# Will this change to a Trainium2 kernel pass its check?

The kernel runs 3 model parts in a row (sdxl, openelm, qwen317) on the 8 cores of one Trainium2 chip. It is written with Tile and Bass and kept as a source tree under src/, which a build step joins into one file. The check builds it, runs it in the instruction-level simulator with the race detector on, and compares the outputs with a reference. The source before the change passes.

## The change

~~~diff
--- a/src/common/exchange.py
+++ b/src/common/exchange.py
@@ -8,17 +8,21 @@
     for dst, src, kind, pattern, sizes in sends:
         inc += cc.remote_dma_broadcast_einops(dst, src, remote_sem=recv, sizes=sizes or None, **{kind: pattern})
     cc.wait_inc(recv, inc, acquire=acquire, block_collective=block)
-def mark(k, cc, sem, delay):
-    cc.remote_sem_update_broadcast(sem, signals=TO_THE_HBM_SIBLING)
-    cc.wait_inc(sem, 1, block_collective=True)
+def mark(k, delay=1, pair=None):
+    if pair:
+        cc, sem = pair
+        cc.remote_sem_update_broadcast(sem, signals=TO_THE_HBM_SIBLING)
+        cc.wait_inc(sem, 1, block_collective=True)
     with section(k, "mark") as s:
         for _ in range(delay):
             s.pool.wait(s.pool, s.pool.did(s.pool.eng.memset(k.t["mark"][:], 0.0)))
         s.finished(s.pool, "mark")
 @contextmanager
-def around(k, groups, stream=None):
-    received = [ap for _, acquire in groups for ap in acquire]
-    with k.tc.collective(replica_groups=ALL, shared_outs=received, sems=len(groups), stream=stream) as cc:
+def around(k, groups, stream=None, output=None):
+    received = [ap for _, acquire in groups for ap in acquire] + ([output[0][:]] if output else [])
+    with k.tc.collective(replica_groups=ALL, shared_outs=received, sems=len(groups) + bool(output), stream=stream) as cc:
+        if output:
+            to_rank_zero(k, cc, [(cc.sems[-1], *output)])
         left = list(zip(cc.sems, groups))
         def send_next():
             recv, (sends, acquire) = left.pop(0)
@@ -31,12 +35,12 @@
         gather(k, cc, cc.sems[1:], pairs, delay)
         if output:
             to_rank_zero(k, cc, [(cc.sems[0], *output)])
-def gather(k, cc, sems, pairs, delay=0):
+def gather(k, cc, sems, pairs, delay=0, block=True):
     counts = [cc.remote_dma_broadcast_einops(dst, src, remote_sem=recv, repeat="R p f -> S p R f") for recv, (dst, src) in zip(sems, pairs)]
     if delay:
-        mark(k, cc, sems[-1], delay)
+        mark(k, delay, (cc, sems[-1]))
     for recv, count, (dst, _) in zip(sems, counts, pairs):
-        cc.wait_inc(recv, count, acquire=[dst], block_collective=True)
+        cc.wait_inc(recv, count, acquire=[dst], block_collective=block)
 def to_rank_zero(k, cc, sends, own=True):
     for rank, arm in arms(k):
         if rank:
--- a/src/common/fold.py
+++ b/src/common/fold.py
@@ -22,8 +22,7 @@
                                      start=first and i == steps[0], stop=last and i == steps[-1])
         counts.append(pe.did(inst))
     return counts
-PIECES = ((0, 2), (2, 5))
-def layer_norm(s, pair, n, gain, bias, xg, xn, st, small, stage, eps, ahead=None, beside=None):
+def layer_norm(s, pair, n, gain, bias, xg, xn, cuts, st, small, stage, eps, ahead=None, beside=None):
     k, pe, act, dve = s.k, s.pe, s.act, s.dve
     bn, mom, tot = st[:, 0:12].rearrange("p (a b) -> p a b", b=6), st[:, 12:14], st[:, 14:18]
     ahead() if ahead else warm(s, 2, stage)
@@ -52,15 +51,15 @@
     dve.wait(dve, dve.did(dve.eng.scalar_tensor_tensor(out=halves(xg[:]), in0=pair[:, :, 0:320], scalar=tot[:, 0:1], in1=halves(gain), op0=Alu.subtract, op1=Alu.mult)))
     beat(s, dve, stage)
     dve.wait(act, a)
-    pieces = [slice(128 * a, 128 * b) for a, b in PIECES]
+    pieces = [slice(128 * a, 128 * b) for a, b in cuts]
     return [dve.did(dve.eng.scalar_tensor_tensor(out=xn[:, c], in0=xg[:, c], scalar=r, in1=bias[:, c], op0=Alu.mult, op1=Alu.add)) for c in pieces]
-def turn(s, xn, ready, outs, banks):
+def turn(s, xn, ready, cuts, outs, banks):
     pe, done = s.pe, []
-    for (a, b), bank, n, lane, out in zip(PIECES, banks, ready, (s.act, s.dve), outs):
+    for (a, b), bank, n, lane, out in zip(cuts, banks, ready, (s.act, s.dve, s.act), outs):
         ps = bank.bitcast(BF16)[:, 0:128 * (b - a)].rearrange("p (j n) -> p j n", j=b - a)
         pe.wait(*n)
         for j in range(a, b):
             inst = pe.eng.transpose(ps[:, j - a, :], xn[:, 128 * j:128 * j + 128], s.k.t["ident"][:, :])
-        done.append(lane.take(pe, pe.did(inst), out, ps.rearrange("p j (c n) -> p j c n", c=2)))
+        done.append((lane, lane.take(pe, pe.did(inst), out, ps.rearrange("p j (c n) -> p j c n", c=2))))
     return done
 
--- a/src/common/outputs.py
+++ b/src/common/outputs.py
@@ -3,9 +3,10 @@
 def own(s, dst, src):
     s.pool.did(s.pool.eng.tensor_copy(dst[:, 0, :], src[:]))
     s.finished(s.pool, dst, src)
-def store(k, rows, last):
-    for rank, _ in arms(k, mybir.EngineType.SP, mybir.EngineType.Activation):
+def store(k, rows, last=False):
+    queues = (k.sp, k.act) if last else (k.sp,)
+    for rank, _ in arms(k, mybir.EngineType.SP, *[mybir.EngineType.Activation] * last):
         if not rank:
-            for i, (out, src) in enumerate(rows + last):
-                (k.act if i > len(rows) else k.sp).dma_start(out=out, in_=src)
+            for i, (out, src) in enumerate(rows):
+                queues[i % len(queues)].dma_start(out=out, in_=src)
 
--- a/src/common/quarter.py
+++ b/src/common/quarter.py
@@ -14,7 +14,7 @@
     width, t = ps.shape[-1], s.k.t
     ss, r, xb = st[:, 0:1], st[:, 1:2], t["rows_bf"][:, 0:width]
     act.wait(pe, n)
-    warm(s, 2, stage)
+    warm(s, 1, stage)
     squares = act.did(act.eng.activation(t["squares"][:, 0:width], ps, Act.Square, accum_out=ss))
     pe.wait(act, squares)
     act.wait(pe, pe.did(pe.eng.matmul(small[:, 0:1], t["pair4"][:, :], ss, start=True, stop=True)))
@@ -24,7 +24,6 @@
     act.wait(act, act.did(act.eng.activation(r, small[:, 0:1], Act.Ln, scale=1.0 / (4 * width), bias=k.eps[eps])))
     beat(s, act, stage)
     dve.wait(act, act.did(act.eng.activation(r, r, Act.Exp, scale=-0.5)))
-    beat(s, act, stage)
     pe.wait(dve, dve.did(dve.eng.tensor_scalar(out=t["diag"][:], in0=t["ident"][:, :], scalar1=r, scalar2=None, op0=Alu.mult)))
     blocks = width // 128
     v = bank[:, 0:width].rearrange("p (j n) -> p j n", j=blocks)
--- a/src/openelm/attn.py
+++ b/src/openelm/attn.py
@@ -1,7 +1,7 @@
 from src.common.arena import BF16
 from src.common.order import section
 from src.common.softmax import divide, exponentials, minus_max
-from src.common.warm import paced, warm
+from src.common.warm import warm
 from src.openelm.config import KEY_HEADS, TOKENS
 from src.openelm.rows import norm_turn
 def attend(s):
@@ -57,19 +57,20 @@
     return pe.did(project(2))
 def sums(t):
     return t.bank("e_attn", "sums")[:, 0:384]
+def start(s):
+    t = s.k.t
+    s.pe.eng.matmul(sums(t), t["identf"][:, :], t["resid"][:, 0:384], start=True, stop=False)
 def run(k):
     t = k.t
     with section(k, "openelm_attn") as s:
         s.early(s.act, t["ste"][:, 20:21], t["e_P"][:, 0, 0:1])
         s.early(s.dve, t["ste"][:, 16:17])
-        s.pe.eng.matmul(sums(t), t["identf"][:, :], t["resid"][:, 0:384], start=True, stop=False)
         warm(s, 2, "e_attn")
-        paced(s, 2, "e_attn")
         n = attend(s)
         counts = norm_turn(s, sums(t), n, [t["e_hSa"][:], t["e_hSb"][:, 0:4, :], t["e_hSb"][:, 4:8, :]], "openelm_g_m", t.bank("e_attn", "small"), t.bank("e_attn", "rows_turned"), "e_attn")
         s.ready(s.dve, counts[0], t["e_hSa"])
         s.ready(s.dve, counts[2], t["e_hSb"])
-        s.finished(s.pe, *(t[x] for x in ("e_qT", "kvR", "ident", "identf", "pair4", "e_mask", "e_v", "e_P", "e_PT", "e_mT", "e_wo", "resid", "rows_bf", "diag", "ste")), *k.pair)
+        s.finished(s.pe, *(t[x] for x in ("e_qT", "kvR", "ident", "pair4", "e_mask", "e_v", "e_P", "e_PT", "e_mT", "e_wo", "rows_bf", "diag", "ste")), *k.pair)
         s.finished(s.act, *(t[x] for x in ("e_P", "ste", "e_PT", "e_mT", "squares", "epsc")), *k.pair)
         s.finished(s.dve, *(t[x] for x in ("e_v", "e_P", "e_PT", "e_mT", "rows_bf", "diag", "ident", "ste", "vecs1", "resid")), *k.pair)
 
--- a/src/openelm/ffn.py
+++ b/src/openelm/ffn.py
@@ -1,10 +1,11 @@
 from src.common.banks import Banks
-from src.common.exchange import all_gather, around, pieces_to_owners
+from src.common.exchange import around, pieces_to_owners
 from src.common.kernel import Act
 from src.common.matmul import gated, partial_sums
 from src.common.order import section
 from src.common.warm import paced, warm
 from src.openelm.config import KT, ROWS, SENT, TOKENS
+from src.qwen317 import rows as intake
 def up(s, banks):
     t, last, first = s.k.t, len(ROWS) - 1, SENT[0]
     pieces_ = [t[f"e_hR{c}"][:].rearrange("p r (i m t) -> p i m r t", i=n, m=2) for c, n in zip("ab", SENT)]
@@ -34,30 +35,29 @@
     t = k.t
     with section(k, "openelm_ffn") as s:
         s.act.eng.preload_act_table(Act.Silu)
-        warm(s, 6, "e_ffn")
-        paced(s, 6, "e_ffn")
+        intake.start(s)
+        warm(s, 3, "e_ffn")
+        paced(s, 5, "e_ffn")
         s.dve.did(s.dve.eng.memset(t["e_hid"][64:128, len(ROWS) - 1, :], 0.0))
         banks = Banks(s, "e_ffn")
         ready = up(s, banks)
         partial_sums(s, banks, lambda a, m: t["e_hid"][:, a, 128 * m:128 * m + 128], lambda a: t["e_wdn"][:, a, :], range(len(ROWS)), ready,
                      pieces(t), (s.act, s.dve, s.act))
-        s.finished(s.pe, "ident", "e_hRa", "e_hRb", "e_wg", "e_wu", "e_wdn", "e_hid")
+        s.finished(s.pe, "ident", "identf", "resid", "e_hRa", "e_hRb", "e_wg", "e_wu", "e_wdn", "e_hid")
         s.finished(s.act, "e_sil", *k.pair)
         s.finished(s.dve, "e_sil", "e_hid", *k.pair)
-def gather(k):
-    all_gather(k, [(k.t["e_hR" + x][:], k.t["e_hS" + x][:].rearrange("p k n -> p (k n)")) for x in "ab"])
+def rows(k):
+    return [(k.t["e_hR" + x][:], k.t["e_hS" + x][:].rearrange("p k n -> p (k n)")) for x in "ab"]
 def exchange(k):
     t = k.t
-    return around(k, pieces_to_owners([(t["e_rsRa"], [(0, t["e_rsS0"])]), (t["e_rsRb"], [(0, t["e_rsS1a"]), (768, t["e_rsS1b"])])]), stream="sums")
-class Total:
-    def __init__(self, s):
-        t = s.k.t
-        self.s, self.p = s, t.bank("q_intake", "sums")[:, 0:384]
-        s.pe.eng.matmul(self.p, t["identf"][:, :], t["resid"][:, 0:384], start=True, stop=False)
-    def take(self):
-        t, pe = self.s.k.t, self.s.pe
-        for m, name in enumerate(("e_rsRa", "e_rsRb")):
-            for q in range(4):
-                inst = pe.eng.matmul(self.p[32 * q:32 * q + 32, :], t["sumE"][:, m].rearrange("p e t -> p (e t)"), t[name][:, 384 * q:384 * q + 384], start=False, stop=m == 1)
-        return self.s.act.take(pe, pe.did(inst), t["y1"][:], self.p)
+    return around(k, pieces_to_owners([(t["e_rsRa"], [(0, t["e_rsS0"])]), (t["e_rsRb"], [(0, t["e_rsS1a"]), (768, t["e_rsS1b"])])]), stream="sums",
+                  output=(t["y0R"], t["y0"]))
+def total(s):
+    t, pe = s.k.t, s.pe
+    p = t.bank("q_intake", "sums")[:, 0:384]
+    pe.eng.matmul(p, t["identf"][:, :], t["resid"][:, 0:384], start=True, stop=False)
+    for m, name in enumerate(("e_rsRa", "e_rsRb")):
+        for q in range(4):
+            inst = pe.eng.matmul(p[32 * q:32 * q + 32, :], t["sumE"][:, m].rearrange("p e t -> p (e t)"), t[name][:, 384 * q:384 * q + 384], start=False, stop=m == 1)
+    return s.act.take(pe, pe.did(inst), t["y1"][:], p)
 
--- a/src/openelm/hand_over.py
+++ b/src/openelm/hand_over.py
@@ -1,6 +1,6 @@
 from src.common.order import section
 from src.common.outputs import own
-from src.openelm import qkv
+from src.openelm import attn, qkv
 from src.openelm.rows import Intake
 from src.sdxl import ffn
 from src.common.warm import paced, warm
@@ -23,7 +23,10 @@
         y0.take()
         kv, q = qkv.project(s, ready)
         qkv.keys(s, kv)
-        qkv.queries(s, q)
+        def next_sums():
+            s.pe.wait(s.dve)
+            attn.start(s)
+        qkv.queries(s, q, next_sums)
         s.finished(s.pe, *(t[x] for x in ("ident", "identf", "pair4", "sumE", "sumO", "lanes7", "rows7", "rsRa", "rsRb", "resid", "rows_bf", "diag", "ste", "e_hT", "e_wq", "e_wkv", "e_rot")), *k.pair)
         s.finished(s.act, *(t[x] for x in ("y0", "hid", "squares", "ste", "epsc", "e_q5", "e_sq")), *k.pair)
         s.finished(s.dve, *(t[x] for x in ("y0", "hid", "rows_bf", "diag", "ident", "ste", "vecs1", "e_hT", "resid", "e_q5", "e_qr", "e_rot", "e_sq", "e_tmp", "e_tab", "e_qT")), *k.pair)
--- a/src/openelm/plan.py
+++ b/src/openelm/plan.py
@@ -4,7 +4,7 @@
              ("kv_turned", (1,), ("small",)), ("q_turned", (2,), ("turned",))],
     "e_attn": [("scores", (0, 1, 2), ()), ("spare", (5,), ()), ("turned", (3, 4, 5), ("spare",)), ("values", (6,), ()), ("sums", (7,), ()),
                ("mixed", (6, 0, 3), ("values", "scores", "turned")), ("small", (1,), ("scores",)), ("rows_turned", (2,), ("scores",))],
-    "e_ffn": [("spare", (7,), ()), ("ring", tuple(range(8)), ("spare",))],
+    "e_ffn": [("picked", (7,), ()), ("spare", (6,), ()), ("ring", tuple(range(7)), ("spare",))],
 }
 REGIONS = [
     ("e_wq", 25600, [128, 12, 768], BF16, "s_ag", "e_in"),
@@ -20,8 +20,8 @@
     ("e_iq", 211072, [128, 1], F32, "s_ag", "s_ffn"),
     ("e_ik", 206080, [128, 256], BF16, "s_ffn", "s_ffn"),
     ("kvR", 125952, [128, 8, 3, 32], BF16, "s_oproj", "e_attn"),
-    ("e_hRa", 150528, [128, 8, 128], BF16, "e_ag", "e_ffn"),
-    ("e_hRb", 152576, [128, 8, 256], BF16, "e_ag", "e_ffn"),
+    ("e_hRa", 127488, [128, 8, 128], BF16, "s_oproj", "e_ffn"),
+    ("e_hRb", 141312, [128, 8, 256], BF16, "s_oproj", "e_ffn"),
     ("e_rsRa", 156672, [128, 1536], BF16, "e_rs", "q_in"),
     ("e_rsRb", 159744, [128, 1536], BF16, "e_rs", "q_in"),
     ("y1R", 61440, [128, 8, 384], BF16, "e_ffn", "end"),
--- a/src/openelm/qkv.py
+++ b/src/openelm/qkv.py
@@ -1,6 +1,6 @@
 from src.common.arena import BF16
 from src.common.kernel import Act, Alu, AX
-from src.common.warm import beat, warm
+from src.common.warm import warm
 from src.openelm.config import EPS
 def project(s, ready):
     t, pe = s.k.t, s.pe
@@ -50,16 +50,17 @@
     m = pe.did(pe.eng.transpose(ps[:, 0:96], t["e_rot"][:, 4:6, :].rearrange("p a n -> p (a n)"), t["ident"][0:96, 0:96]))
     act.wait(pe, m)
     s.ready(act, act.did(act.eng.copy(t["e_kvS"][:], ps[:, 0:96])), t["e_kvS"])
-def queries(s, n):
+def queries(s, n, meanwhile):
     t, pe, act, dve, heads = s.k.t, s.pe, s.act, s.dve, Turn(s, slice(0, 4))
     p = t.pair_of("e_in", "products")[0:96, 0, 0:256]
     a = act.take(pe, n, t["e_q5"][:, 0:4, :], p)
     squares = act.did(act.eng.activation(heads.sq, p, Act.Square))
-    beat(s, act, "e_in", 2)
     dve.wait(act, a)
     turned = heads.products()
     dve.wait(act, squares)
     act.wait(dve, dve.did(dve.eng.tensor_reduce(out=heads.ss, in_=heads.sq, axis=AX.X, op=Alu.add)))
+    meanwhile()
+    warm(s, 2, "e_in")
     pe.wait(dve, heads.scale(turned, heads.rstd()))
     pq = t.bank("e_in", "q_turned")[0:64].bitcast(BF16)[:, 0:384].rearrange("p (g n) -> p g n", g=4)
     for g in range(4):
@@ -67,7 +68,6 @@
     dve.wait(pe, pe.did(inst))
     for j in range(3):
         dve.did(dve.eng.tensor_copy(t["e_qT"][:, j, :].rearrange("p (g e) -> p g e", g=4), pq[:, :, 32 * j:32 * j + 32]))
-    warm(s, 1, "e_in")
 def sends(k):
     t = k.t
     return [(t["kvR"][:].rearrange("p r j e -> p r (j e)"), t["e_kvS"][:], "repeat", "R p f -> S p R f", {})], [t["kvR"][:]]
--- a/src/qwen317/ffn.py
+++ b/src/qwen317/ffn.py
@@ -6,8 +6,6 @@
 from src.common.order import section
 from src.common.outputs import store
 from src.common.warm import paced, warm
-from src.openelm import hand_over
-from src.qwen317 import intake
 from src.qwen317.config import HALF, HIDDEN, KT
 def gains(s):
     t = s.k.t
@@ -83,8 +81,6 @@
     t = k.t
     with k.tc.collective(replica_groups=ALL, shared_outs=[t["q_rsR"][:], t["y2R"][:, 1:8, :]], sems=2) as cc:
         issue(cc, cc.sems[0], [to_owners(t["q_rsR"][:, 512 * n:512 * n + 512], t[f"q_rsS{n}"]) for n in range(4)], [t["q_rsR"][:]])
-        hand_over.own_out(k)
-        intake.own_out(k)
         total(k)
         to_rank_zero(k, cc, [(cc.sems[1], t["y2R"], t["y2R"][:, 0, :])], own=False)
 def total(k):
@@ -110,5 +106,5 @@
         s.finished(pe, k.pair[2], t["pickQ"], t["resid"], t["ident"], t["sumQ"], t["q_rsR"])
 def store_out(k):
     out = k.outs[2].rearrange("(r t) (q f) -> (t q) r f", r=8, q=4)
-    store(k, hand_over.rows_out(k) + intake.rows_out(k), [(out[32 * i:32 * i + 32], k.t["y2R"][32 * i:32 * i + 32]) for i in range(2)])
+    store(k, [(out[32 * i:32 * i + 32], k.t["y2R"][32 * i:32 * i + 32]) for i in range(2)], last=True)
 
--- a/src/qwen317/intake.py
+++ b/src/qwen317/intake.py
@@ -1,11 +1,10 @@
 from src.common.order import section
-from src.common.outputs import own
-from src.common.quarter import Picked, rms_turn
-from src.common.warm import paced, warm
-from src.openelm import ffn
+from src.common.outputs import own, store
+from src.common.quarter import rms_turn
+from src.common.warm import warm
+from src.openelm import ffn, hand_over
+from src.qwen317 import rows
 from src.qwen317.config import EPS
-PIECES = [(0, 0, 0, 0, 384), (0, 384, 1, 0, 128), (1, 0, 1, 128, 256), (1, 256, 2, 0, 256),
-          (2, 0, 2, 256, 128), (2, 128, 3, 0, 384), (3, 0, 0, 0, 384), (3, 384, 1, 0, 128)]
 def run(k):
     t = k.t
     with section(k, "openelm_to_qwen") as s:
@@ -14,28 +13,25 @@
         s.early(s.act, t["squares"][:, 0:1], t["ste"][:, 0:1])
         s.early(dve, t["rows_bf"][:, 0:1], t["diag"][:, 0:1])
         s.seal(s.act)
-        ps, y1 = t.bank("q_intake", "picked"), ffn.Total(s)
-        picked = Picked(s, ps, PIECES)
-        picked.add(lambda q: t["identf"][:, 32 * q:32 * q + 32], lambda q, f: t["resid"][:, f], first=True)
         warm(s, 2, "q_intake")
-        paced(s, 3, "q_intake")
-        n = picked.add(lambda q: t["sumE"][:, 0].rearrange("p e t -> p (e t)"), lambda q, f: t["e_rsRa"][:, 384 * q + f.start:384 * q + f.stop], last=True)
+        ps, n = rows.finish(s)
         v, m = rms_turn(s, ps, n, t["ste"], t.bank("q_intake", "small"), t.bank("q_intake", "turned"), EPS, "q_intake")
         out = t["q_hS"][:].rearrange("p (j q) n -> p j q n", j=4)
         dve.wait(pe, m)
         for j in range(4):
             n = dve.did(dve.eng.tensor_copy(out[:, j], v[:, j, 0:96].rearrange("p (q n) -> p q n", q=3)[:, :, 0:16]))
         s.ready(dve, n, t["q_hS"])
-        s.ready(s.act, y1.take(), t["y1"])
+        s.ready(s.act, ffn.total(s), t["y1"])
+        dve.wait(pe)
         dve.did(dve.eng.tensor_copy(t["resid"][:, 0:512], ps))
-        s.finished(pe, *(t[x] for x in ("e_rsRa", "e_rsRb", "identf", "ident", "sumE", "pair4", "resid", "rows_bf", "diag", "ste")), *k.pair[0:3])
-        s.finished(s.act, *(t[x] for x in ("squares", "ste", "epsc")), *k.pair[0:3])
-        s.finished(dve, *(t[x] for x in ("rows_bf", "diag", "ident", "ste", "resid")), *k.pair[0:3])
-def own_out(k):
+        s.finished(pe, *(t[x] for x in ("e_rsRa", "e_rsRb", "identf", "ident", "sumE", "pair4", "resid", "rows_bf", "diag", "ste")), *k.pair)
+        s.finished(s.act, *(t[x] for x in ("squares", "ste", "epsc")), *k.pair)
+        s.finished(dve, *(t[x] for x in ("rows_bf", "diag", "ident", "ste", "resid")), *k.pair)
+def store_out(k):
+    t = k.t
+    hand_over.own_out(k)
     with section(k, "own_y1") as s:
-        own(s, k.t["y1R"], k.t["y1"])
-def rows_out(k):
-    t = k.t
+        own(s, t["y1R"], t["y1"])
     out = k.outs[1].rearrange("(h r v) (q f) -> q h v r f", h=2, r=8, q=4)
-    return [(out[q, h], t["y1R"][32 * q + 16 * h:32 * q + 16 * h + 16]) for q in range(4) for h in range(2)]
+    store(k, hand_over.rows_out(k) + [(out[q, h], t["y1R"][32 * q + 16 * h:32 * q + 16 * h + 16]) for q in range(4) for h in range(2)])
 
--- a/src/qwen317/plan.py
+++ b/src/qwen317/plan.py
@@ -1,13 +1,13 @@
 from src.common.arena import F32, BF16
 BANKS = {
-    "q_intake": [("sums", (0,), ()), ("picked", (2,), ()), ("small", (3,), ()), ("turned", (4,), ()), ("spare", (5,), ())],
+    "q_intake": [("sums", (0,), ()), ("small", (3,), ()), ("turned", (4,), ()), ("spare", (5,), ())],
     "q_ffn": [("gated", (0, 1, 2, 3), ()), ("turned", (4, 5), ()), ("spare", (7,), ()), ("down", (6, 7, 0, 1), ("gated", "spare"))],
     "q_sum": [("sums", (2, 3), ()), ("spare", (4,), ())],
 }
 REGIONS = [
     *((f"q_wg{i}", 12288 * i, [128, 8, 768], BF16, "s_rs", "q_ffn") for i in range(2)),
     *((f"q_wu{i}", 24576 + 12288 * i, [128, 8, 768], BF16, "e_ag", "q_ffn") for i in range(2)),
-    *((f"q_wdn{a}", 105472 + 12288 * a, [128, 3, 2048], BF16, "e_ag", "q_ffn") for a in range(2)),
+    *((f"q_wdn{a}", 105472 + 12288 * a, [128, 3, 2048], BF16, "e_rs", "q_ffn") for a in range(2)),
     ("pickQ", 211136, [128, 64], F32, "s_ffn", "q_sum"),
     ("q_hR", 147456, [128, 8, 192], BF16, "q_ag", "q_ffn"),
     ("q_rsR", 156672, [128, 2048], BF16, "q_rs", "q_sum"),
--- /dev/null
+++ b/src/qwen317/rows.py
@@ -0,0 +1,12 @@
+from src.common.quarter import Picked
+PIECES = [(0, 0, 0, 0, 384), (0, 384, 1, 0, 128), (1, 0, 1, 128, 256), (1, 256, 2, 0, 256),
+          (2, 0, 2, 256, 128), (2, 128, 3, 0, 384), (3, 0, 0, 0, 384), (3, 384, 1, 0, 128)]
+def picked(s):
+    return Picked(s, s.k.t.bank("e_ffn", "picked"), PIECES)
+def start(s):
+    t = s.k.t
+    picked(s).add(lambda q: t["identf"][:, 32 * q:32 * q + 32], lambda q, f: t["resid"][:, f], first=True)
+def finish(s):
+    t, p = s.k.t, picked(s)
+    return p.ps, p.add(lambda q: t["sumE"][:, 0].rearrange("p e t -> p (e t)"), lambda q, f: t["e_rsRa"][:, 384 * q + f.start:384 * q + f.stop], last=True)
+
--- a/src/schedule.py
+++ b/src/schedule.py
@@ -37,7 +37,7 @@
         with cross.exchange(k) as exchange:
             rows.first(k)
             exchange.rows()
-            stream.go("gate1", "up0", got=["h2Ra", "h2Rb"])
+            stream.go("gate1", "up0", got=["h2Ra", "h2Rb"], behind=True)
             cross.run(k)
             exchange.sums()
             stream.go("up1", sent=["coS0", "coS1"], got=["coR0", "coR1"])
@@ -47,20 +47,20 @@
             stream.go("down0", "down1", "e_qkv", "e_wo0", "e_wo1", "e_gate", sent=["h3Sa"])
             ffn.run(k)
             exchange.hidden_sums()
-            stream.go("e_wo2", "e_up", *q("gate", 0, 1), sent=["rsS0", "rsS1", "rsS2", "rsS3a", "rsS3b"])
+            stream.go("e_wo2", "e_up", sent=["rsS0", "rsS1", "rsS2", "rsS3a", "rsS3b"])
             hand_over.run(k)
             exchange.keys()
-            exchange.output()
-        stream.go("e_down", *q("gate", 1, 3), sent=["e_kvS"])
-        e_attn.run(k)
-        e_ffn.gather(k)
-        stream.go(*q("gate", 3, 8), *q("up", 0, 3), sent=["e_hSa", "e_hSb"])
+            stream.go("e_down", *q("gate", 0, 2), sent=["e_kvS"])
+            e_attn.run(k)
+            exchange.next_gather()
         with e_ffn.exchange(k):
+            stream.go(*q("gate", 2, 8), *q("up", 0, 2), sent=["e_hSa", "e_hSb"])
             e_ffn.run(k)
-        stream.go(*q("up", 3, 7), sent=["e_rsS0", "e_rsS1a", "e_rsS1b"])
+        stream.go(*q("up", 2, 6), sent=["e_rsS0", "e_rsS1a", "e_rsS1b"])
         q_intake.run(k)
         q_ffn.gather(k)
-        stream.go(*q("up", 7, 8), *q("down", 0, 4), behind=True)
+        stream.go(*q("up", 6, 8), *q("down", 0, 4), behind=True)
+        q_intake.store_out(k)
         q_ffn.run(k)
         q_ffn.exchange(k)
         q_ffn.store_out(k)
--- a/src/sdxl/config.py
+++ b/src/sdxl/config.py
@@ -7,5 +7,6 @@
 BLOCKS = 5
 CKV = 160
 HIDDEN = 5
-ROWS_SENT = (0, 1, 5, 6), (2, 3, 4, 7, 8, 9)
+PAIR_CUTS, GATHER_CUTS = ((0, 3), (3, 5)), ((0, 1), (1, 3), (3, 5))
+PAIR_TILES, GATHER_TILES = ([[5 * c + j for c in range(2) for j in range(a, b)] for a, b in cuts] for cuts in (PAIR_CUTS, GATHER_CUTS))
 
--- a/src/sdxl/cross.py
+++ b/src/sdxl/cross.py
@@ -1,15 +1,15 @@
 from contextlib import contextmanager
 from src.common.arena import BF16
-from src.common.exchange import beside, gather, issue, to_rank_zero, to_sibling
-from src.common.fold import PIECES, project
+from src.common.exchange import beside, gather, issue, mark, to_sibling
+from src.common.fold import project
 from src.common.order import section
 from src.common.softmax import divide, exponentials, minus_max
 from src.common.warm import warm
-from src.openelm import qkv as e_qkv
+from src.openelm import ffn as e_ffn, qkv as e_qkv
 from src.sdxl import ffn
-from src.sdxl.config import BLOCKS, ROWS_SENT, SCALE
+from src.sdxl.config import BLOCKS, PAIR_CUTS, PAIR_TILES, SCALE
 GROUPS = ((0, 0, 3), (0, 3, 2), (1, 0, 3), (1, 3, 2))
-TILES = [kk for piece in ROWS_SENT for kk in piece]
+TILES = [kk for piece in PAIR_TILES for kk in piece]
 def turn_keys(s):
     t, pe, act = s.k.t, s.pe, s.act
     view = t.bank("rows", "keys_turned").bitcast(BF16).rearrange("p (k n) -> p k n", k=8)[:, 0:BLOCKS, :]
@@ -30,7 +30,7 @@
     def queries(self, g, lane):
         s, t, (side, first, n) = self.s, self.s.k.t, GROUPS[g]
         ps = t.bank("cross", "queries", g).rearrange("p (b n) -> p b n", b=8)
-        piece = lambda kk: next((x, kk % 5 - a) for x, (a, b) in zip("ab", PIECES) if a <= kk % 5 < b)
+        piece = lambda kk: next((x, kk % 5 - a) for x, (a, b) in zip("ab", PAIR_CUTS) if a <= kk % 5 < b)
         rows = lambda kk: t[("h2S", "h2R")[side] + piece(kk)[0]][:, kk // 5, piece(kk)[1], :]
         for b in range(n):
             for kk in TILES:
@@ -132,20 +132,21 @@
         self.k, self.cc = k, cc
     def rows(self):
         to_sibling(self.k, self.cc, self.cc.sems[0:1], [(self.k.t["h2R" + x], self.k.t["h2S" + x]) for x in "ab"])
+        mark(self.k)
     def sums(self):
         to_sibling(self.k, self.cc, self.cc.sems[1:2], [(self.k.t[f"coR{b}"], self.k.t[f"coS{b}"]) for b in range(2)])
     def gather(self):
-        gather(self.k, self.cc, self.cc.sems[2:4], ffn.rows(self.k))
+        gather(self.k, self.cc, self.cc.sems[2:5], ffn.rows(self.k))
     def hidden_sums(self):
-        for recv, (sends, acquire) in zip(self.cc.sems[4:6], ffn.sums(self.k)):
+        for recv, (sends, acquire) in zip(self.cc.sems[5:7], ffn.sums(self.k)):
             issue(self.cc, recv, sends, acquire)
     def keys(self):
-        issue(self.cc, self.cc.sems[6], *e_qkv.sends(self.k))
-    def output(self):
-        to_rank_zero(self.k, self.cc, [(self.cc.sems[7], self.k.t["y0R"], self.k.t["y0"])])
+        issue(self.cc, self.cc.sems[7], *e_qkv.sends(self.k))
+    def next_gather(self):
+        gather(self.k, self.cc, self.cc.sems[8:10], e_ffn.rows(self.k), block=False)
 @contextmanager
 def exchange(k):
-    names = "h2Ra", "h2Rb", "coR0", "coR1", "h3Ra", "h3Rb", "rsRa", "rsRb", "kvR", "y0R"
-    with beside(k, [k.t[n][:] for n in names], 8) as cc:
+    names = "h2Ra", "h2Rb", "coR0", "coR1", "h3Ra", "h3Rb", "h3Rc", "rsRa", "rsRb", "kvR", "e_hRa", "e_hRb"
+    with beside(k, [k.t[n][:] for n in names], 10) as cc:
         yield Exchange(k, cc)
 
--- a/src/sdxl/ffn.py
+++ b/src/sdxl/ffn.py
@@ -8,12 +8,12 @@
 from src.common.setup import ROWS7
 from src.common.warm import paced, warm
 from src.openelm import tables
-from src.sdxl.config import HIDDEN, ROWS_SENT
+from src.sdxl.config import GATHER_TILES, HIDDEN
 def pieces(t):
     return [(m, 0, t[f"rsS{m}"]) for m in range(3)] + [(3, 0, t["rsS3a"]), (3, 640, t["rsS3b"])]
 def up(s, banks):
     t, rows = s.k.t, {}
-    for name, tiles_ in zip(("h3Ra", "h3Rb"), ROWS_SENT):
+    for name, tiles_ in zip(("h3Ra", "h3Rb", "h3Rc"), GATHER_TILES):
         view = t[name][:].rearrange("p r (k m t) -> p k m r t", k=len(tiles_), m=4)
         rows |= {kk: view[:, i] for i, kk in enumerate(tiles_)}
     gates, ups, done, order = {}, {}, {-2: 0, -1: 0}, list(rows)
@@ -26,7 +26,7 @@
         if n:
             out[i] = q, ps, n
     ahead = 8 - HIDDEN
-    for steps in ROWS_SENT[:-1]:
+    for steps in GATHER_TILES[:-1]:
         for i in range(HIDDEN):
             product(gates, t["s_wg"], i, steps)
             if i < ahead:
@@ -35,9 +35,9 @@
         done[i] = gated(s, banks, gates[i], ups[i], t["gel"][:, i % 2, :], done[i - 2], t["hid"][:, i, :], Act.Gelu_apprx_tanh,
                         vec(s.k, "sdxl_b_gate", i), vec(s.k, "sdxl_b_up", i))
     for i in range(HIDDEN):
-        product(gates, t["s_wg"], i, ROWS_SENT[-1])
+        product(gates, t["s_wg"], i, GATHER_TILES[-1])
         if i < ahead:
-            product(ups, t["s_wu"], i, ROWS_SENT[-1])
+            product(ups, t["s_wu"], i, GATHER_TILES[-1])
             hidden(i)
     for i in range(ahead, HIDDEN):
         product(ups, t["s_wu"], i)
@@ -58,11 +58,11 @@
         ready = up(s, banks)
         partial_sums(s, banks, lambda i, m: t["hid"][:, i, 128 * m:128 * m + 128], lambda i: t["s_wdn"][:, i, :], range(HIDDEN), ready,
                      pieces(t), (s.dve, s.act, s.act))
-        s.finished(s.pe, "ident", "vstage1", "h3Ra", "h3Rb", "s_wg", "s_wu", "s_wdn", "hid")
+        s.finished(s.pe, "ident", "vstage1", "h3Ra", "h3Rb", "h3Rc", "s_wg", "s_wu", "s_wdn", "hid")
         s.finished(s.act, "gel", "vecs1", *k.pair)
         s.finished(s.dve, "gel", "hid", "vecs1", *k.pair)
 def rows(k):
-    return [(k.t["h3R" + x][:], k.t["h3S" + x][:].rearrange("p c j n -> p (c j n)")) for x in "ab"]
+    return [(k.t["h3R" + x][:], k.t["h3S" + x][:].rearrange("p c j n -> p (c j n)")) for x in "abc"]
 def sums(k):
     t = k.t
     return pieces_to_owners([(t["rsRa"], [(1280 * m, t[f"rsS{m}"]) for m in range(3)]), (t["rsRb"], [(0, t["rsS3a"]), (640, t["rsS3b"])])])
--- a/src/sdxl/loads.py
+++ b/src/sdxl/loads.py
@@ -15,8 +15,8 @@
         out["w" + n] = [(dst, dst[:, a:b, :], w[:, a:b, :]) for a, b in zip(cuts, cuts[1:])]
     for n in ("gate", "up"):
         dst, w = t["s_w" + n[0]], tiles(ins["sdxl_w_" + n])
-        for i in range(2):
-            out[f"{n}{i}"] = [(dst, dst[:, 5 * i:5 * i + 5, :], w[:, 5 * i:5 * i + 5, :])]
+        for i, (a, b) in enumerate(((0, 7), (7, 10))):
+            out[f"{n}{i}"] = [(dst, dst[:, a:b, :], w[:, a:b, :])]
     for i, load in enumerate(in_columns(t["s_wdn"], t["s_wdn"][:], tiles(ins["sdxl_w_down"]))):
         out[f"down{i}"] = [load]
     return out
--- a/src/sdxl/plan.py
+++ b/src/sdxl/plan.py
@@ -5,7 +5,7 @@
     "attn": [("scores", (0, 1), ()), ("turned", (2, 3), ()), ("mixed", (4, 4, 4), ()), ("spare", (7,), ()), ("product", (6,), ()),
              ("out0", (5, 7, 6), ("product", "spare")), ("out1", (0, 1, 3, 2), ("scores", "turned")), ("idle", (4,), ("mixed",))],
     "rows": [("sums", (0, 1), ()), ("spread", (2, 3, 4, 5), ()), ("small", (2,), ("spread",)),
-             ("turned", (3, 2), ("spread", "small")), ("keys_turned", (7,), ()), ("next", (4, 5), ("spread",)), ("spare", (6,), ())],
+             ("keys_turned", (7,), ()), ("turned", (3, 2, 7), ("spread", "small", "keys_turned")), ("next", (4, 5), ("spread",)), ("spare", (6,), ())],
     "cross": [("next", (4, 5), ()), ("queries", (6, 7, 6, 7), ()), ("scores", (0, 1, 2, 3), ()), ("spare", (7,), ("queries",)),
               ("turned", (0, 1, 2, 3), ("scores",)), ("mixed", (6, 7, 6, 7), ("queries", "spare")), ("theirs", (2, 3), ("turned",))],
     "ffn": [("spare", (7,), ()), ("vectors", (6,), ()), ("ring", tuple(range(8)), ("spare", "vectors"))],
@@ -29,9 +29,8 @@
     ("norm4", 25600, [128, 4, 640], BF16, "s_rows", "s_rows"),
     ("xg", 105472, [128, 640], F32, "s_rows", "s_rows"),
     *((f"opR{m}", 37120 + 2560 * m, [128, 1280], BF16, "s_self", "s_oproj") for m in range(2)),
-    ("ckvR", 141312, [128, 8, 320], BF16, "s_self", "s_rows"),
-    ("h3Ra", 146432, [128, 8, 256], BF16, "s_oproj", "s_ffn"),
-    ("h3Rb", 150528, [128, 8, 384], BF16, "s_oproj", "s_ffn"),
+    ("ckvR", 141312, [128, 8, 320], BF16, "s_self", "s_mix"),
+    *((f"h3R{c}", a, [128, 8, 128 * n], BF16, "s_oproj", "s_ffn") for c, a, n in (("a", 146432, 1), ("b", 148480, 2), ("c", 152576, 2))),
     ("rsRa", 156672, [128, 3840], BF16, "s_oproj", "e_in"),
     ("rsRb", 164352, [128, 1280], BF16, "s_oproj", "e_in"),
     ("y0R", 166912, [128, 8, 640], BF16, "s_oproj", "end"),
@@ -54,8 +53,8 @@
     ("ckT", 92160 + 1280, [128, 5, 128], BF16, "s_rows", "s_rows"),
     ("c_xn", 94720, [128, 640], BF16, "s_rows", "s_rows"),
     *((f"{n}H", 90880 + 1280 * i, [128, 640], BF16, "s_oproj", "s_rows") for i, n in enumerate(("ck", "cv"))),
-    *((f"h2{x}a", 85760 + 1280 * i, [128, 2, 2, 64], BF16, "s_rows", "s_rows") for i, x in enumerate("SR")),
-    *((f"h2{x}b", 86272 + 1280 * i, [128, 2, 3, 64], BF16, "s_rows", "s_rows") for i, x in enumerate("SR")),
+    *((f"h2{x}a", 85760 + 1280 * i, [128, 2, 3, 64], BF16, "s_rows", "s_rows") for i, x in enumerate("SR")),
+    *((f"h2{x}b", 86528 + 1280 * i, [128, 2, 2, 64], BF16, "s_rows", "s_rows") for i, x in enumerate("SR")),
     *((f"co{x}{b}", 88320 + 640 * (2 * i + b), [128, 320], BF16, "s_rows", "s_rows") for i, x in enumerate("SR") for b in range(2)),
     ("cqT", 96000, [128, 10, 64], BF16, "s_rows", "s_rows"),
     ("cmT", 97280, [128, 10, 64], BF16, "s_rows", "s_rows"),
@@ -63,8 +62,7 @@
     ("cPT", 101120, [128, 10, 128], BF16, "s_rows", "s_rows"),
     ("stc", 103680, [128, 32], F32, "s_rows", "s_rows"),
     ("f_xn", 103808, [128, 640], BF16, "s_rows", "s_rows"),
-    ("h3Sa", 139776, [128, 2, 2, 64], BF16, "s_rows", "s_ag"),
-    ("h3Sb", 140288, [128, 2, 3, 64], BF16, "s_rows", "s_ag"),
+    *((f"h3S{c}", a, [128, 2, n, 64], BF16, "s_rows", "s_ag") for c, a, n in (("a", 139776, 1), ("b", 140032, 2), ("c", 140544, 2))),
     ("hid", 187392, [128, 5, 512], BF16, "s_ffn", "s_ffn"),
     ("gel", 192512, [128, 2, 512], BF16, "s_ffn", "s_ffn"),
     *((f"rsS{m}", 194560 + 2560 * m, [128, 1280], BF16, "s_ffn", "s_rs") for m in range(3)),
--- a/src/sdxl/rows.py
+++ b/src/sdxl/rows.py
@@ -2,12 +2,12 @@
 from src.common.order import section
 from src.common.warm import warm
 from src.sdxl import cross
-from src.sdxl.config import EPS
-def norm(s, sums, n, i, xn, pieces, **shadow):
+from src.sdxl.config import EPS, GATHER_CUTS, PAIR_CUTS
+def norm(s, sums, n, i, xn, cuts, pieces, **shadow):
     t = s.k.t
-    n = layer_norm(s, sums, n, t["norm4"][:, 2 * i, :], t["norm4"][:, 2 * i + 1, :], t["xg"], xn, t["stl"], t.bank("rows", "small"), "rows", EPS, **shadow)
-    n = turn(s, xn, [(s.dve, m) for m in n], [x[:].rearrange("p c j n -> p j c n") for x in pieces], t.banks("rows", "turned"))
-    for lane, m, x in zip((s.act, s.dve), n, pieces):
+    n = layer_norm(s, sums, n, t["norm4"][:, 2 * i, :], t["norm4"][:, 2 * i + 1, :], t["xg"], xn, cuts, t["stl"], t.bank("rows", "small"), "rows", EPS, **shadow)
+    n = turn(s, xn, [(s.dve, m) for m in n], cuts, [x[:].rearrange("p c j n -> p j c n") for x in pieces], t.banks("rows", "turned"))
+    for (lane, m), x in zip(n, pieces):
         s.ready(lane, m, x)
 def spread(s):
     t, put = s.k.t, []
@@ -40,7 +40,7 @@
         start_from(s, again, t["xr"], t["turnX"], 0)
         add_row(s, again, 1)
         n = add_partial(s, sums)
-        norm(s, sums, n, 0, t["c_xn"], (t["h2Sa"], t["h2Sb"]), ahead=lambda: add_partial(s, again, last=False),
+        norm(s, sums, n, 0, t["c_xn"], PAIR_CUTS, (t["h2Sa"], t["h2Sb"]), ahead=lambda: add_partial(s, again, last=False),
              beside=lambda: cross.turn_keys(s))
         s.finished(s.pe, "opR0", "opR1", "sumF", "xr", "turnX", "rows7", "lanes7", "ident", "pair2", "ckH", "c_xn", "stl", *k.pair)
         s.seal(s.act, s.dve)
@@ -54,10 +54,10 @@
         s.early(s.act, t["cmT"][:, 1, 0:1])
         for b in range(2):
             counts.append(s.pe.did(s.pe.eng.matmul(sums[:, b, 0:320], t["ident"][:, :], t[f"coR{b}"][:], start=False, stop=True)))
-        norm(s, sums, counts, 1, t["f_xn"], (t["h3Sa"], t["h3Sb"]))
+        norm(s, sums, counts, 1, t["f_xn"], GATHER_CUTS, (t["h3Sa"], t["h3Sb"], t["h3Sc"]))
         s.dve.did(s.dve.eng.tensor_copy(halves(t["resid"][:]), sums[:, :, 0:320]))
         s.finished(s.pe, "coR0", "coR1", "ident", "pair2", "f_xn", "stl", *k.pair[1:])
         s.seal(s.act)
-        s.finished(s.act, "stl", "epsc", "cmT", k.pair[1])
+        s.finished(s.act, "stl", "epsc", "cmT", k.pair[1], k.pair[3])
         s.finished(s.dve, "resid", "norm4", "xg", "stl", "f_xn", "cmT", *k.pair[1:3])
 
~~~

## Review

The diff splits the Picked accumulator of src/common/quarter.py between two sections, started in openelm_ffn and finished in openelm_to_qwen. What state does Picked hold, and which waits does rms_turn keep once the diff drops one beat there?

~~~text
$ cat -n src/common/quarter.py | sed -n '1,50p'
1	from src.common.kernel import Act, Alu
2	from src.common.warm import beat, warm
3	class Picked:
4	    def __init__(self, s, ps, pieces):
5	        self.s, self.ps, self.pieces = s, ps, pieces
6	    def add(self, lhs, rhs, first=False, last=False):
7	        quarters = [piece[0] for piece in self.pieces]
8	        for i, (q, a, rows, f, n) in enumerate(self.pieces):
9	            start, stop = first and q not in quarters[:i], last and q not in quarters[i + 1:]
10	            inst = self.s.pe.eng.matmul(self.ps[32 * q:32 * q + 32, a:a + n], lhs(rows), rhs(rows, slice(f, f + n)), start=start, stop=stop)
11	        return self.s.pe.did(inst) if last else None
12	def rms_turn(s, ps, n, st, small, bank, eps, stage):
13	    k, pe, act, dve = s.k, s.pe, s.act, s.dve
14	    width, t = ps.shape[-1], s.k.t
15	    ss, r, xb = st[:, 0:1], st[:, 1:2], t["rows_bf"][:, 0:width]
16	    act.wait(pe, n)
17	    warm(s, 2, stage)
18	    squares = act.did(act.eng.activation(t["squares"][:, 0:width], ps, Act.Square, accum_out=ss))
19	    pe.wait(act, squares)
20	    act.wait(pe, pe.did(pe.eng.matmul(small[:, 0:1], t["pair4"][:, :], ss, start=True, stop=True)))
21	    dve.wait(act, squares)
22	    dve.did(dve.eng.tensor_copy(xb, ps))
23	    warm(s, 1, stage)
24	    act.wait(act, act.did(act.eng.activation(r, small[:, 0:1], Act.Ln, scale=1.0 / (4 * width), bias=k.eps[eps])))
25	    beat(s, act, stage)
26	    dve.wait(act, act.did(act.eng.activation(r, r, Act.Exp, scale=-0.5)))
27	    beat(s, act, stage)
28	    pe.wait(dve, dve.did(dve.eng.tensor_scalar(out=t["diag"][:], in0=t["ident"][:, :], scalar1=r, scalar2=None, op0=Alu.mult)))
29	    blocks = width // 128
30	    v = bank[:, 0:width].rearrange("p (j n) -> p j n", j=blocks)
31	    for j in range(blocks):
32	        inst = pe.eng.matmul(v[:, j, :], xb[:, j:width:blocks], t["diag"][:], start=True, stop=True)
33	    return v, pe.did(inst)
~~~

Picked holds only the section, the bank and the pieces passed in and no record of progress, and rms_turn orders lines 28 to 32 by pe.wait(dve). The new hand_over hunk calls s.pe.wait(s.dve) with no count. How do section, wait, did, early, finished and seal behave in src/common/order.py, imported by the attn.py hunk?

~~~text
$ cat -n src/common/order.py | sed -n '1,80p'
1	from contextlib import contextmanager
2	from concourse import mybir
3	class Lane:
4	    def __init__(self, name, eng, sem):
5	        self.name, self.eng, self.sem = name, eng, sem
6	        self.start()
7	    def start(self):
8	        self.n, self.seen = 0, {}
9	    def did(self, inst):
10	        inst.then_inc(self.sem, 1)
11	        self.n += 1
12	        return self.n
13	    def wait(self, lane, n=None):
14	        n = lane.n if n is None else n
15	        if self.seen.get(lane.name, 0) < n:
16	            self.eng.wait_ge(lane.sem, n)
17	            self.seen[lane.name] = n
18	    def copy(self, out, src, scale=None):
19	        if self.name == "act":
20	            return self.did(self.eng.copy(out, src) if scale is None else self.eng.activation(out, src, mybir.ActivationFunctionType.Copy, scale=scale))
21	        if scale is None:
22	            return self.did(self.eng.tensor_copy(out, src))
23	        return self.did(self.eng.tensor_scalar(out=out, in0=src, scalar1=scale, scalar2=None, op0=mybir.AluOpType.mult))
24	    def take(self, pe, n, out, src, scale=None):
25	        self.wait(pe, n)
26	        return self.copy(out, src, scale)
27	class Section:
28	    def __init__(self, k, done):
29	        self.k, self.done, self.last, self.sealed = k, done, [], []
30	        self.pe, self.act, self.dve, self.pool = (k.lanes[n] for n in ("pe", "act", "dve", "pool"))
31	        for lane in k.lanes.values():
32	            lane.start()
33	    def ready(self, lane, n, *tensors):
34	        self.done.setdefault((lane.sem, n), []).extend(t[:] for t in tensors)
35	    def finished(self, lane, *tensors):
36	        self.last.append((lane, [self.k.t[t] if isinstance(t, str) else t for t in tensors]))
37	    def early(self, lane, *parts):
38	        for part in parts:
39	            if lane.name == "act":
40	                lane.did(lane.eng.copy(part, self.k.t["epsc"][0:part.shape[0], 0:1]))
41	            else:
42	                lane.did(lane.eng.memset(part, 0.0))
43	        lane.wait(lane)
44	    def touch(self, bank, *tensors):
45	        for t in tensors:
46	            col = self.k.t[t][:, 0, 0:1]
47	            self.pe.eng.matmul(bank[0:1, 0:1], col, col, start=True, stop=True)
48	    def seal(self, *lanes):
49	        self.sealed += lanes
50	    def close(self):
51	        for lane in self.sealed:
52	            mark = self.k.t["seal_" + lane.name]
53	            lane.did(lane.eng.copy(mark[:], self.k.t["epsc"][0:1, 0:1]) if lane.name == "act" else lane.eng.memset(mark[:], 0.0))
54	            self.finished(lane, mark)
55	        for lane, tensors in self.last:
56	            self.ready(lane, lane.n, *tensors)
57	@contextmanager
58	def section(k, name):
59	    done = {}
60	    with k.tc.tile_critical(name=name, done=done):
61	        s = Section(k, done)
62	        yield s
63	        s.close()
~~~

Lane.wait at lines 13 to 17 covers counted instructions up to lane.n and skips when a larger count was seen. The hand_over hunk starts the e_attn sums early. What precedes next_sums on the lanes there?

~~~text
$ cat -n src/openelm/hand_over.py | sed -n '1,50p'
1	from src.common.order import section
2	from src.common.outputs import own
3	from src.openelm import qkv
4	from src.openelm.rows import Intake
5	from src.sdxl import ffn
6	from src.common.warm import paced, warm
7	def run(k):
8	    t = k.t
9	    with section(k, "sdxl_to_openelm") as s:
10	        s.act.eng.preload_act_table_set("natural_log_exp_and_others")
11	        s.early(s.act, t["hid"][:, 0, 0:1], t["squares"][:, 0:1], t["ste"][:, 0:1], t["e_q5"][:, 0, 0:1])
12	        s.early(s.dve, t["hid"][:, 1, 0:1], t["rows_bf"][:, 0:1], t["diag"][:, 0:1], t["e_hT"][:, 0, 0:1], t["e_q5"][:, 4, 0:1], t["e_qr"][:, 4, 0:1], t["e_tmp"][:, 0, 0, 0:1], t["e_rot"][:, 0, 0:1])
13	        s.act.wait(s.dve)
14	        s.seal(s.act)
15	        y0, rows = ffn.Total(s), Intake(s)
16	        paced(s, 2, "e_in")
17	        for m in range(3):
18	            rows.add(m, "rsRa", 1280 * m)
19	        y0.first()
20	        n = rows.add(3, "rsRb", 0, last=True)
21	        y0.last()
22	        ready = rows.norm(n)
23	        y0.take()
24	        kv, q = qkv.project(s, ready)
25	        qkv.keys(s, kv)
26	        qkv.queries(s, q)
27	        s.finished(s.pe, *(t[x] for x in ("ident", "identf", "pair4", "sumE", "sumO", "lanes7", "rows7", "rsRa", "rsRb", "resid", "rows_bf", "diag", "ste", "e_hT", "e_wq", "e_wkv", "e_rot")), *k.pair)
28	        s.finished(s.act, *(t[x] for x in ("y0", "hid", "squares", "ste", "epsc", "e_q5", "e_sq")), *k.pair)
29	        s.finished(s.dve, *(t[x] for x in ("y0", "hid", "rows_bf", "diag", "ident", "ste", "vecs1", "e_hT", "resid", "e_q5", "e_qr", "e_rot", "e_sq", "e_tmp", "e_tab", "e_qT")), *k.pair)
30	def own_out(k):
31	    with section(k, "own_y0") as s:
32	        own(s, k.t["y0R"], k.t["y0"])
33	def rows_out(k):
34	    t = k.t
35	    out = k.outs[0].rearrange("(h r u) (c f) -> c h u r f", h=2, r=8, c=2)
36	    return [(out[c, h], t["y0R"][64 * c + 32 * h:64 * c + 32 * h + 32]) for c in range(2) for h in range(2)]
~~~

The hand_over hunk imports Intake from src/openelm/rows.py. Which lane writes resid in rows.py, and do its writes come before the new matmul?

~~~text
$ cat -n src/openelm/rows.py | sed -n '1,60p'
1	from src.common.consts import vec
2	from src.common.kernel import Alu
3	from src.common.quarter import Picked, rms_turn
4	from src.common.setup import ROWS7
5	from src.openelm.config import EPS, KT, OWN
6	PIECES = [(0, 0, 0, 0, 384), (1, 0, 0, 384, 256), (1, 256, 1, 0, 128), (2, 0, 1, 128, 384), (3, 0, 1, 512, 128), (3, 128, 0, 0, 256)]
7	def norm_turn(s, ps, n, outs, gain, small, bank, stage=None):
8	    t, dve, third = s.k.t, s.dve, KT // 3
9	    v, m = rms_turn(s, ps, n, t["ste"], small, bank, EPS, stage)
10	    dve.wait(s.pe, m)
11	    counts = []
12	    for j, out in enumerate(outs):
13	        g = vec(s.k, gain, third * j, third).unsqueeze(2).broadcast_to([128, third, OWN])
14	        counts.append(dve.did(dve.eng.tensor_tensor(out=out, in0=v[:, j, :].rearrange("p (q n) -> p q n", q=4), in1=g, op=Alu.mult)))
15	    dve.did(dve.eng.tensor_copy(t["resid"][:, 0:384], ps))
16	    return counts
17	class Intake:
18	    def __init__(self, s):
19	        self.s, t = s, s.k.t
20	        self.ps = t.bank("e_in", "picked")
21	        self.picked = Picked(s, self.ps, PIECES)
22	        b = ROWS7.index("b_down")
23	        self.picked.add(lambda c: t["identf"][:, 64 * c + 1:64 * c + 64:2], lambda c, f: t["resid"][:, f], first=True)
24	        self.picked.add(lambda c: t["lanes7"][:, b, 64 * c:64 * c + 32], lambda c, f: t["rows7"][:, f])
25	    def add(self, m, name, at, last=False):
26	        t = self.s.k.t
27	        return self.picked.add(lambda c: t["sumO"][:, m, :], lambda c, f: t[name][:, at + 640 * c + f.start:at + 640 * c + f.stop], last=last)
28	    def norm(self, n):
29	        t = self.s.k.t
30	        return norm_turn(self.s, self.ps[:, 0:384], n, [t["e_hT"][:, a:a + 4, :] for a in (0, 4, 8)], "openelm_g_a", t.bank("e_in", "small"), t.bank("e_in", "turned"), "e_in")
~~~

Resid is copied by dve at rows.py line 15 inside norm_turn, and the new pe.wait(dve) covers it; bank 7 is still unshown. The diff also cuts the e_ffn ring to seven banks. How does src/common/banks.py, imported by openelm/ffn.py, hand out ring banks?

~~~text
$ cat -n src/common/banks.py | sed -n '1,60p'
1	class Banks:
2	    def __init__(self, s, stage):
3	        order = s.k.t.uses[stage]["ring"]
4	        self.s, self.order, self.i, self.free = s, list(order), 0, {}
5	    def take(self):
6	        q = self.order[self.i % len(self.order)]
7	        self.i += 1
8	        if q in self.free:
9	            self.s.pe.wait(*self.free[q])
10	        return q, self.s.k.pair[q // 2][:, q % 2, :]
11	    def read(self, q, lane, n):
12	        self.free[q] = (lane, n)
13	        return lane, n
~~~

The sums of e_attn lie in bank 7 by the diff context, and two region lines move e_hRa and e_hRb earlier. Do the printed banks of e_in, and the regions around offsets 127488 and 141312, leave these places free for the longer lives?

~~~text
$ cat -n src/openelm/plan.py | sed -n '1,60p'
1	from src.common.arena import F32, BF16
2	BANKS = {
3	    "e_in": [("picked", (0,), ()), ("small", (1,), ()), ("turned", (2,), ()), ("spare", (3,), ()), ("products", (4, 5), ()), ("sums", (6, 7), ()),
4	             ("kv_turned", (1,), ("small",)), ("q_turned", (2,), ("turned",))],
5	    "e_attn": [("scores", (0, 1, 2), ()), ("spare", (5,), ()), ("turned", (3, 4, 5), ("spare",)), ("values", (6,), ()), ("sums", (7,), ()),
6	               ("mixed", (6, 0, 3), ("values", "scores", "turned")), ("small", (1,), ("scores",)), ("rows_turned", (2,), ("scores",))],
7	    "e_ffn": [("spare", (7,), ()), ("ring", tuple(range(8)), ("spare",))],
8	}
9	REGIONS = [
10	    ("e_wq", 25600, [128, 12, 768], BF16, "s_ag", "e_in"),
11	    ("e_wkv", 44032, [128, 2, 12, 192], BF16, "s_ag", "e_in"),
12	    ("e_wo", 53248, [128, 6, 1536], BF16, "s_ag", "e_attn"),
13	    ("e_wg", 71680, [128, 12, 448], BF16, "s_ag", "e_ffn"),
14	    ("e_wu", 82432, [128, 12, 448], BF16, "s_rs", "e_ffn"),
15	    ("e_wdn", 93184, [128, 4, 1536], BF16, "s_ag", "e_ffn"),
16	    ("e_tab", 207360, [96, 4, 5, 32], F32, "s_ffn", "e_in"),
17	    ("e_mask", 209920, [128, 256], BF16, "s_ffn", "e_attn"),
18	    ("e_cs", 210688, [96, 2, 32], BF16, "s_ag", "s_ffn"),
19	    ("e_g", 210816, [96, 2, 64], BF16, "s_ag", "s_ffn"),
20	    ("e_iq", 211072, [128, 1], F32, "s_ag", "s_ffn"),
21	    ("e_ik", 206080, [128, 256], BF16, "s_ffn", "s_ffn"),
22	    ("kvR", 125952, [128, 8, 3, 32], BF16, "s_oproj", "e_attn"),
23	    ("e_hRa", 150528, [128, 8, 128], BF16, "e_ag", "e_ffn"),
24	    ("e_hRb", 152576, [128, 8, 256], BF16, "e_ag", "e_ffn"),
25	    ("e_rsRa", 156672, [128, 1536], BF16, "e_rs", "q_in"),
26	    ("e_rsRb", 159744, [128, 1536], BF16, "e_rs", "q_in"),
27	    ("y1R", 61440, [128, 8, 384], BF16, "e_ffn", "end"),
28	    ("ste", 132352, [128, 32], F32, "e_in", "q_in"),
29	    ("rows_bf", 177152, [128, 512], BF16, "e_in", "q_in"),
30	    ("squares", 193536, [128, 512], BF16, "e_in", "q_in"),
31	    ("diag", 211392, [128, 128], BF16, "e_in", "q_in"),
32	    ("e_hT", 178176, [128, 12, 32], BF16, "e_in", "e_in"),
33	    ("e_q5", 179200, [96, 5, 64], F32, "e_in", "e_in"),
34	    ("e_qr", 186880, [96, 5, 64], F32, "e_in", "e_in"),
35	    ("e_tmp", 180480, [96, 4, 5, 32], F32, "e_in", "e_in"),
36	    ("e_rot", 183040, [96, 6, 64], BF16, "e_in", "e_in"),
37	    ("e_kvS", 183808, [128, 96], BF16, "e_in", "e_kv"),
38	    ("e_qT", 184064, [64, 3, 128], BF16, "e_in", "e_attn"),
39	    ("e_v", 184832, [128, 3, 2, 64], BF16, "e_attn", "e_attn"),
40	    ("e_P", 185600, [128, 3, 256], BF16, "e_attn", "e_attn"),
41	    ("e_sq", 185600, [96, 5, 64], F32, "e_in", "e_in"),
42	    ("e_PT", 187392, [128, 3, 2, 128], BF16, "e_attn", "e_attn"),
43	    ("e_mT", 188928, [128, 6, 32], BF16, "e_attn", "e_attn"),
44	    ("e_hSa", 189440, [128, 4, 32], BF16, "e_attn", "e_ag"),
45	    ("e_hSb", 189696, [128, 8, 32], BF16, "e_attn", "e_ag"),
46	    ("e_hid", 190208, [128, 4, 256], BF16, "e_ffn", "e_ffn"),
47	    ("e_sil", 192512, [128, 2, 256], BF16, "e_ffn", "e_ffn"),
48	    ("e_rsS0", 194560, [128, 1536], BF16, "e_ffn", "e_rs"),
49	    *((f"e_rsS1{c}", 197632 + 1536 * i, [128, 768], BF16, "e_ffn", "e_rs") for i, c in enumerate("ab")),
50	    ("y1", 200704, [128, 384], BF16, "q_in", "end"),
51	]
~~~

The sdxl plan hunk moves turned to banks 3, 2 and 7, shortens ckvR to s_mix and recuts h3S and h3R. Which sdxl regions live at 127488 to 146432 and when, as the e_hR tiles now start at s_oproj?

~~~text
$ cat -n src/sdxl/plan.py | sed -n '1,76p'
1	from src.common.arena import F32, BF16
2	BANKS = {
3	    "ln1": [("turned", (0, 1, 2), ()), ("vectors", (7,), ()), ("spare", (6,), ())],
4	    "qkv": [("spare", (6,), ()), ("k", (4, 5), ()), ("v", (7, 0), ()), ("q", (1, 2), ()), ("last", (3,), ()), ("mem", (4, 5), ("k",))],
5	    "attn": [("scores", (0, 1), ()), ("turned", (2, 3), ()), ("mixed", (4, 4, 4), ()), ("spare", (7,), ()), ("product", (6,), ()),
6	             ("out0", (5, 7, 6), ("product", "spare")), ("out1", (0, 1, 3, 2), ("scores", "turned")), ("idle", (4,), ("mixed",))],
7	    "rows": [("sums", (0, 1), ()), ("spread", (2, 3, 4, 5), ()), ("small", (2,), ("spread",)),
8	             ("turned", (3, 2), ("spread", "small")), ("keys_turned", (7,), ()), ("next", (4, 5), ("spread",)), ("spare", (6,), ())],
9	    "cross": [("next", (4, 5), ()), ("queries", (6, 7, 6, 7), ()), ("scores", (0, 1, 2, 3), ()), ("spare", (7,), ("queries",)),
10	              ("turned", (0, 1, 2, 3), ("scores",)), ("mixed", (6, 7, 6, 7), ("queries", "spare")), ("theirs", (2, 3), ("turned",))],
11	    "ffn": [("spare", (7,), ()), ("vectors", (6,), ()), ("ring", tuple(range(8)), ("spare", "vectors"))],
12	}
13	REGIONS = [
14	    ("s_wq", 0, [128, 10, 320], BF16, "setup", "s_self"),
15	    ("s_wk", 6400, [128, 10, 320], BF16, "setup", "s_self"),
16	    ("s_wv", 12800, [128, 10, 320], BF16, "setup", "s_self"),
17	    ("s_wckv", 19200, [128, 2, 16, 160], BF16, "setup", "s_self"),
18	    ("s_wo", 29440, [128, 3, 1280], BF16, "setup", "s_self"),
19	    *((f"opS0{c}", 47360 + 1024 * i, [128, n], BF16, "s_self", "s_mix") for i, (c, n) in enumerate(zip("abc", (512, 512, 256)))),
20	    *((f"opS1{c}", 49920 + 1280 * i, [128, 640], BF16, "s_self", "s_mix") for i, c in enumerate("ab")),
21	    ("s_wcq", 60160, [128, 10, 640], BF16, "setup", "s_rows"),
22	    ("s_wco", 72960, [128, 5, 1280], BF16, "setup", "s_rows"),
23	    ("s_wg", 0, [128, 10, 640], BF16, "s_mix", "s_ffn"),
24	    ("s_wu", 12800, [128, 10, 640], BF16, "s_mix", "s_ffn"),
25	    ("s_wdn", 111360, [128, 5, 1280], BF16, "s_mix", "s_ffn"),
26	    ("stl", 105088, [128, 20], F32, "s_rows", "s_rows"),
27	    ("resid", 133376, [128, 640], F32, "s_oproj", "end"),
28	    ("rows7", 135936, [128, 640], BF16, "setup", "e_in"),
29	    ("norm4", 25600, [128, 4, 640], BF16, "s_rows", "s_rows"),
30	    ("xg", 105472, [128, 640], F32, "s_rows", "s_rows"),
31	    *((f"opR{m}", 37120 + 2560 * m, [128, 1280], BF16, "s_self", "s_oproj") for m in range(2)),
32	    ("ckvR", 141312, [128, 8, 320], BF16, "s_self", "s_rows"),
33	    ("h3Ra", 146432, [128, 8, 256], BF16, "s_oproj", "s_ffn"),
34	    ("h3Rb", 150528, [128, 8, 384], BF16, "s_oproj", "s_ffn"),
35	    ("rsRa", 156672, [128, 3840], BF16, "s_oproj", "e_in"),
36	    ("rsRb", 164352, [128, 1280], BF16, "s_oproj", "e_in"),
37	    ("y0R", 166912, [128, 8, 640], BF16, "s_oproj", "end"),
38	    *((f"x{j}", 156672 + 2560 * j, [128, 1280], BF16, "setup", "s_self") for j in range(2)),
39	    *((f"xn{j}", 161792 + 2560 * j, [128, 1280], BF16, "s_self", "s_self") for j in range(2)),
40	    ("st1", 132608, [128, 64], F32, "s_self", "s_self"),
41	    ("st2", 132864, [128, 30], F32, "s_self", "s_self"),
42	    ("hT", 177152, [128, 10, 256], BF16, "s_self", "s_self"),
43	    *((name, a, [128, 2, 256], BF16, "s_self", "s_self") for name, a in (("qT", 187392), ("kTo", 188928), ("kTr", 190464))),
44	    *((name, a, [64, 256], BF16, "s_self", "s_self") for name, a in (("qT2", 188416), ("kTo2", 189952), ("kTr2", 191488))),
45	    ("vo", 192000, [128, 2, 320], BF16, "s_self", "s_self"),
46	    ("vr", 193280, [128, 2, 320], BF16, "s_self", "s_self"),
47	    ("P", 194560, [128, 4, 512], BF16, "s_self", "s_self"),
48	    ("PT", 198656, [128, 3, 4, 256], BF16, "s_self", "s_self"),
49	    ("mixS", 52480, [128, 3, 256], BF16, "setup", "s_self"),
50	    ("xr", 204800, [128, 640], BF16, "setup", "s_oproj"),
51	    ("mem", 111360, [128, 2048], BF16, "setup", "s_self"),
52	    ("memT", 115456, [128, 16, 128], BF16, "s_self", "s_self"),
53	    ("ckvS", 138752, [128, 320], BF16, "s_self", "s_mix"),
54	    ("ckT", 92160 + 1280, [128, 5, 128], BF16, "s_rows", "s_rows"),
55	    ("c_xn", 94720, [128, 640], BF16, "s_rows", "s_rows"),
56	    *((f"{n}H", 90880 + 1280 * i, [128, 640], BF16, "s_oproj", "s_rows") for i, n in enumerate(("ck", "cv"))),
57	    *((f"h2{x}a", 85760 + 1280 * i, [128, 2, 2, 64], BF16, "s_rows", "s_rows") for i, x in enumerate("SR")),
58	    *((f"h2{x}b", 86272 + 1280 * i, [128, 2, 3, 64], BF16, "s_rows", "s_rows") for i, x in enumerate("SR")),
59	    *((f"co{x}{b}", 88320 + 640 * (2 * i + b), [128, 320], BF16, "s_rows", "s_rows") for i, x in enumerate("SR") for b in range(2)),
60	    ("cqT", 96000, [128, 10, 64], BF16, "s_rows", "s_rows"),
61	    ("cmT", 97280, [128, 10, 64], BF16, "s_rows", "s_rows"),
62	    ("cP", 98560, [128, 10, 128], BF16, "s_rows", "s_rows"),
63	    ("cPT", 101120, [128, 10, 128], BF16, "s_rows", "s_rows"),
64	    ("stc", 103680, [128, 32], F32, "s_rows", "s_rows"),
65	    ("f_xn", 103808, [128, 640], BF16, "s_rows", "s_rows"),
66	    ("h3Sa", 139776, [128, 2, 2, 64], BF16, "s_rows", "s_ag"),
67	    ("h3Sb", 140288, [128, 2, 3, 64], BF16, "s_rows", "s_ag"),
68	    ("hid", 187392, [128, 5, 512], BF16, "s_ffn", "s_ffn"),
69	    ("gel", 192512, [128, 2, 512], BF16, "s_ffn", "s_ffn"),
70	    *((f"rsS{m}", 194560 + 2560 * m, [128, 1280], BF16, "s_ffn", "s_rs") for m in range(3)),
71	    *((f"rsS3{c}", 202240 + 1280 * i, [128, 640], BF16, "s_ffn", "s_rs") for i, c in enumerate("ab")),
72	    ("y0", 204800, [128, 640], BF16, "e_in", "end"),
73	]
~~~

Offsets: kvR ends at 125952+1536=127488, where e_hRa begins and ends at 129536; h3R a, b, c abut to 156672; bank 7 is the second bank of sums in e_in, last used by y0. The diff moves sends between collectives. What do the exchange helpers wait for and acquire?

~~~text
$ cat -n src/common/exchange.py | sed -n '1,80p'
1	from contextlib import contextmanager
2	from concourse.tile import TO_THE_HBM_SIBLING
3	from src.common.order import section
4	from src.common.peers import arms, route
5	ALL = [list(range(8))]
6	def issue(cc, recv, sends, acquire, block=False):
7	    inc = 0
8	    for dst, src, kind, pattern, sizes in sends:
9	        inc += cc.remote_dma_broadcast_einops(dst, src, remote_sem=recv, sizes=sizes or None, **{kind: pattern})
10	    cc.wait_inc(recv, inc, acquire=acquire, block_collective=block)
11	def mark(k, cc, sem, delay):
12	    cc.remote_sem_update_broadcast(sem, signals=TO_THE_HBM_SIBLING)
13	    cc.wait_inc(sem, 1, block_collective=True)
14	    with section(k, "mark") as s:
15	        for _ in range(delay):
16	            s.pool.wait(s.pool, s.pool.did(s.pool.eng.memset(k.t["mark"][:], 0.0)))
17	        s.finished(s.pool, "mark")
18	@contextmanager
19	def around(k, groups, stream=None):
20	    received = [ap for _, acquire in groups for ap in acquire]
21	    with k.tc.collective(replica_groups=ALL, shared_outs=received, sems=len(groups), stream=stream) as cc:
22	        left = list(zip(cc.sems, groups))
23	        def send_next():
24	            recv, (sends, acquire) = left.pop(0)
25	            issue(cc, recv, sends, acquire)
26	        yield send_next
27	        while left:
28	            send_next()
29	def all_gather(k, pairs, delay=0, output=None):
30	    with k.tc.collective(replica_groups=ALL, shared_outs=[dst for dst, _ in pairs] + ([output[0][:]] if output else []), sems=len(pairs) + 2) as cc:
31	        gather(k, cc, cc.sems[1:], pairs, delay)
32	        if output:
33	            to_rank_zero(k, cc, [(cc.sems[0], *output)])
34	def gather(k, cc, sems, pairs, delay=0):
35	    counts = [cc.remote_dma_broadcast_einops(dst, src, remote_sem=recv, repeat="R p f -> S p R f") for recv, (dst, src) in zip(sems, pairs)]
36	    if delay:
37	        mark(k, cc, sems[-1], delay)
38	    for recv, count, (dst, _) in zip(sems, counts, pairs):
39	        cc.wait_inc(recv, count, acquire=[dst], block_collective=True)
40	def to_rank_zero(k, cc, sends, own=True):
41	    for rank, arm in arms(k):
42	        if rank:
43	            for recv, dst, src in sends:
44	                cc.remote_dma(dst[:, rank, :], src[:], remote_sem=recv, **route(arm, rank, 0)[0])
45	        else:
46	            cc.wait_entry_barrier(synchronizes=[])
47	            for recv, dst, _ in sends:
48	                cc.wait_inc(recv, sum(route(arm, 0, r)[1] for r in range(1, 8)), acquire=[dst[:, 0 if own else 1:8, :]])
49	def to_owners(dst, src):
50	    return dst, src[:], "rearrange", "R (S t) f -> S (R t) f", {}
51	def pieces_to_owners(pieces):
52	    return [([to_owners(dst[:, a:a + src.shape[-1]], src) for a, src in parts], [dst[:]]) for dst, parts in pieces]
53	def to_sibling(k, cc, sems, pairs, own=None):
54	    for rank, arm in arms(k):
55	        keywords, engines = route(arm, rank, rank ^ 1)
56	        sends = own[1](rank ^ 1) if own else []
57	        for dst, src in sends:
58	            cc.remote_dma(dst, src, remote_sem=sems[-1], **keywords)
59	        shared = len(sems) == 1
60	        for recv, (dst, src) in zip(sems * (len(pairs) if shared else 1), pairs):
61	            cc.remote_dma(dst[:], src[:], remote_sem=recv, **keywords)
62	        if own:
63	            cc.wait_inc(sems[-1], engines * len(sends), acquire=[own[0][:]])
64	        if shared:
65	            cc.wait_inc(sems[0], engines * len(pairs), acquire=[dst[:] for dst, _ in pairs])
66	        else:
67	            for recv, (dst, _) in zip(sems, pairs):
68	                cc.wait_inc(recv, engines, acquire=[dst[:]])
69	@contextmanager
70	def beside(k, received, n):
71	    with k.tc.collective(replica_groups=ALL, shared_outs=received, sems=n, stream="siblings", alternate_barrier_sems=True) as cc:
72	        yield cc
~~~

The lifetime names s_mix, s_oproj, e_rs and the stream order decide the overlaps of ckvR with e_hRb and of q_wdn with e_hRa. What order does src/schedule.py run, and which phases does it open?

~~~text
$ cat -n src/schedule.py | sed -n '1,75p'
1	from src.common import consts, setup
2	from src.common.order import section
3	from src.common.stream import Stream
4	from src.openelm import attn as e_attn, ffn as e_ffn, hand_over, loads as e_loads, plan as e_plan, tables
5	from src.qwen317 import ffn as q_ffn, intake as q_intake, loads as q_loads, plan as q_plan
6	from src.sdxl import attn, cross, cross_kv, ffn, loads as s_loads, plan as s_plan, qkv, rows
7	STEPS = ["setup", "s_self", "s_ckv", "s_mix", "s_oproj", "s_cq", "s_rows", "s_ag", "s_ffn", "s_rs", "e_in", "e_kv", "e_attn", "e_ag", "e_ffn", "e_rs",
8	         "q_in", "q_ag", "q_ffn", "q_rs", "q_sum", "end"]
9	def plan(k):
10	    for table in (consts.REGIONS, s_plan.REGIONS, e_plan.REGIONS, q_plan.REGIONS):
11	        k.t.place_all(table)
12	    for table in (s_plan.BANKS, e_plan.BANKS, q_plan.BANKS):
13	        k.t.plan_banks(table)
14	    return Stream(k, s_loads.loads(k) | e_loads.loads(k) | q_loads.loads(k))
15	def q(what, a, b):
16	    return [f"q_{what}{i}" for i in range(a, b)]
17	def run(k):
18	    stream = plan(k)
19	    with k.tc.manual_schedule():
20	        setup.load_first(k)
21	        stream.go("x", "qkv")
22	        with section(k, "constants") as s:
23	            consts.make(s)
24	        stream.go("ckv", "wo")
25	        setup.load_rows(k)
26	        stream.go("wcq", "wco")
27	        qkv.run(k)
28	        qkv.exchange(k)
29	        with attn.exchange(k) as send_next:
30	            setup.load(k)
31	            attn.run(k)
32	            send_next()
33	            with section(k, "sums") as s:
34	                consts.make_sums(s)
35	        stream.go("gate0", sent=["opS0a", "opS0b", "opS0c", "opS1a", "opS1b", "ckvS"])
36	        cross_kv.halves(k)
37	        with cross.exchange(k) as exchange:
38	            rows.first(k)
39	            exchange.rows()
40	            stream.go("gate1", "up0", got=["h2Ra", "h2Rb"])
41	            cross.run(k)
42	            exchange.sums()
43	            stream.go("up1", sent=["coS0", "coS1"], got=["coR0", "coR1"])
44	            rows.last(k)
45	            exchange.gather()
46	            setup.burst(k, "small_tables", k.pool, tables.small_loads(k))
47	            stream.go("down0", "down1", "e_qkv", "e_wo0", "e_wo1", "e_gate", sent=["h3Sa"])
48	            ffn.run(k)
49	            exchange.hidden_sums()
50	            stream.go("e_wo2", "e_up", *q("gate", 0, 1), sent=["rsS0", "rsS1", "rsS2", "rsS3a", "rsS3b"])
51	            hand_over.run(k)
52	            exchange.keys()
53	            exchange.output()
54	        stream.go("e_down", *q("gate", 1, 3), sent=["e_kvS"])
55	        e_attn.run(k)
56	        e_ffn.gather(k)
57	        stream.go(*q("gate", 3, 8), *q("up", 0, 3), sent=["e_hSa", "e_hSb"])
58	        with e_ffn.exchange(k):
59	            e_ffn.run(k)
60	        stream.go(*q("up", 3, 7), sent=["e_rsS0", "e_rsS1a", "e_rsS1b"])
61	        q_intake.run(k)
62	        q_ffn.gather(k)
63	        stream.go(*q("up", 7, 8), *q("down", 0, 4), behind=True)
64	        q_ffn.run(k)
65	        q_ffn.exchange(k)
66	        q_ffn.store_out(k)
~~~

ckvR now ends its life at s_mix and its bytes at 141312 go to e_hRb from s_oproj; the diff also touches the banks that Total of sdxl ffn shares. Which lines read ckvR, and where are turned, keys_turned and bank uses resolved?

~~~text
$ grep -rnE 'ckvR|keys_turned|"s_mix"|hidden_sums|def bank|def banks|def pair_of|self\.uses|\.uses|class Total|def (spare|warm|paced|beat)|"turned"|own_out' src
src/sdxl/cross_kv.py:31:    return [(t["ckvR"][:], t["ckvS"][:], "repeat", "R p f -> S p R f", {})], [t["ckvR"][:]]
src/sdxl/cross_kv.py:36:            src = t["ckvR"][:].rearrange("p (h r) (a f) -> p h a r f", h=2, a=2)[:, bass.ds(k.pool_pid() % 2, 1), i].squeeze(1)
src/sdxl/cross_kv.py:38:        s.finished(s.pool, "ckvR")
src/sdxl/cross.py:15:    view = t.bank("rows", "keys_turned").bitcast(BF16).rearrange("p (k n) -> p k n", k=8)[:, 0:BLOCKS, :]
src/sdxl/cross.py:60:        self.ps[g] = s.k.t.bank("cross", "turned", g).bitcast(BF16).rearrange("p (b n) -> p b n", b=8)[:, 0:n, :]
src/sdxl/cross.py:139:    def hidden_sums(self):
src/sdxl/attn.py:37:        pt = t.bank("attn", "turned", hd % 2).bitcast(BF16).rearrange("p (k n) -> p k n", k=4)
src/sdxl/rows.py:9:    n = turn(s, xn, [(s.dve, m) for m in n], [x[:].rearrange("p c j n -> p j c n") for x in pieces], t.banks("rows", "turned"))
src/sdxl/plan.py:3:    "ln1": [("turned", (0, 1, 2), ()), ("vectors", (7,), ()), ("spare", (6,), ())],
src/sdxl/plan.py:5:    "attn": [("scores", (0, 1), ()), ("turned", (2, 3), ()), ("mixed", (4, 4, 4), ()), ("spare", (7,), ()), ("product", (6,), ()),
src/sdxl/plan.py:6:             ("out0", (5, 7, 6), ("product", "spare")), ("out1", (0, 1, 3, 2), ("scores", "turned")), ("idle", (4,), ("mixed",))],
src/sdxl/plan.py:8:             ("turned", (3, 2), ("spread", "small")), ("keys_turned", (7,), ()), ("next", (4, 5), ("spread",)), ("spare", (6,), ())],
src/sdxl/plan.py:10:              ("turned", (0, 1, 2, 3), ("scores",)), ("mixed", (6, 7, 6, 7), ("queries", "spare")), ("theirs", (2, 3), ("turned",))],
src/sdxl/plan.py:19:    *((f"opS0{c}", 47360 + 1024 * i, [128, n], BF16, "s_self", "s_mix") for i, (c, n) in enumerate(zip("abc", (512, 512, 256)))),
src/sdxl/plan.py:20:    *((f"opS1{c}", 49920 + 1280 * i, [128, 640], BF16, "s_self", "s_mix") for i, c in enumerate("ab")),
src/sdxl/plan.py:23:    ("s_wg", 0, [128, 10, 640], BF16, "s_mix", "s_ffn"),
src/sdxl/plan.py:24:    ("s_wu", 12800, [128, 10, 640], BF16, "s_mix", "s_ffn"),
src/sdxl/plan.py:25:    ("s_wdn", 111360, [128, 5, 1280], BF16, "s_mix", "s_ffn"),
src/sdxl/plan.py:32:    ("ckvR", 141312, [128, 8, 320], BF16, "s_self", "s_rows"),
src/sdxl/plan.py:53:    ("ckvS", 138752, [128, 320], BF16, "s_self", "s_mix"),
src/sdxl/ffn.py:69:class Total:
src/sdxl/ln1.py:19:    banks = t.banks("ln1", "turned")
src/qwen317/intake.py:23:        v, m = rms_turn(s, ps, n, t["ste"], t.bank("q_intake", "small"), t.bank("q_intake", "turned"), EPS, "q_intake")
src/qwen317/intake.py:34:def own_out(k):
src/qwen317/plan.py:3:    "q_intake": [("sums", (0,), ()), ("picked", (2,), ()), ("small", (3,), ()), ("turned", (4,), ()), ("spare", (5,), ())],
src/qwen317/plan.py:4:    "q_ffn": [("gated", (0, 1, 2, 3), ()), ("turned", (4, 5), ()), ("spare", (7,), ()), ("down", (6, 7, 0, 1), ("gated", "spare"))],
src/qwen317/ffn.py:42:        ps = t.bank("q_ffn", "turned", a).bitcast(BF16)[:, 0:HALF].rearrange("p (b n) -> p b n", b=3)
src/qwen317/ffn.py:86:        hand_over.own_out(k)
src/qwen317/ffn.py:87:        intake.own_out(k)
src/schedule.py:7:STEPS = ["setup", "s_self", "s_ckv", "s_mix", "s_oproj", "s_cq", "s_rows", "s_ag", "s_ffn", "s_rs", "e_in", "e_kv", "e_attn", "e_ag", "e_ffn", "e_rs",
src/schedule.py:49:            exchange.hidden_sums()
src/common/warm.py:1:def warm(s, n, stage, use="spare", cut=1):
src/common/warm.py:7:def beat(s, lane, stage, n=1, use="spare"):
src/common/warm.py:10:def paced(s, n, stage, use="spare"):
src/common/arena.py:7:        self.nc, self.steps, self.regions, self.at, self.uses = nc, steps, [], {}, {}
src/common/arena.py:18:            self.uses[stage] = {use: banks for use, banks, _ in uses}
src/common/arena.py:19:    def banks(self, stage, use):
src/common/arena.py:20:        return [self.pair[q // 2][:, q % 2, :] for q in self.uses[stage][use]]
src/common/arena.py:21:    def bank(self, stage, use, i=0):
src/common/arena.py:23:    def pair_of(self, stage, use, i=0):
(50 lines in all)
~~~

Banks.take waits only if the bank is in free, so a wrap onto a still accumulating bank would go unguarded. ckvR's reader is the pool at cross_kv.py 36-37, called at schedule line 36 before the collective. How many banks does openelm ffn up hold at once, against the ring now cut to seven?

~~~text
$ cat -n src/openelm/ffn.py | sed -n '1,66p'
1	from src.common.banks import Banks
2	from src.common.exchange import all_gather, around, pieces_to_owners
3	from src.common.kernel import Act
4	from src.common.matmul import gated, partial_sums
5	from src.common.order import section
6	from src.common.warm import paced, warm
7	from src.openelm.config import KT, ROWS, SENT, TOKENS
8	def up(s, banks):
9	    t, last, first = s.k.t, len(ROWS) - 1, SENT[0]
10	    pieces_ = [t[f"e_hR{c}"][:].rearrange("p r (i m t) -> p i m r t", i=n, m=2) for c, n in zip("ab", SENT)]
11	    h = [piece[:, i] for piece, n in zip(pieces_, SENT) for i in range(n)]
12	    inside = [[(0, w, 128 * a)] for a in range(last) for w in ("e_wg", "e_wu")] + [[(0, "e_wg", 384), (64, "e_wu", 384)]]
13	    taken = [banks.take() for _ in inside]
14	    def product(b, steps):
15	        n = 128 // len(inside[b])
16	        for i in steps:
17	            for p, w, col in inside[b]:
18	                inst = s.pe.eng.matmul(taken[b][1][p:p + n, 0:TOKENS], t[w][:, 3 * (i % 4) + i // 4, col:col + n], h[i],
19	                                       start=i == 0, stop=i == KT - 1)
20	        return s.pe.did(inst) if steps[-1] == KT - 1 else None
21	    for b in range(len(inside)):
22	        product(b, range(first))
23	    done, rest = {-2: 0, -1: 0}, range(first, KT)
24	    for a in range(last):
25	        gate, up_ = ((taken[b][0], taken[b][1][:, 0:TOKENS], product(b, rest)) for b in (2 * a, 2 * a + 1))
26	        done[a] = gated(s, banks, gate, up_, t["e_sil"][:, a % 2, :], done[a - 2], t["e_hid"][:, a, :], Act.Silu)
27	    (q, ps), n = taken[-1], product(len(inside) - 1, rest)
28	    done[last] = gated(s, banks, (q, ps[0:64, 0:TOKENS], n), (q, ps[64:128, 0:TOKENS], n), t["e_sil"][64:128, last % 2, :], done[last - 2],
29	                       t["e_hid"][0:64, last, :], Act.Silu)
30	    return {a: (s.dve, done[a]) for a in range(last + 1)}
31	def pieces(t):
32	    return [(0, 0, t["e_rsS0"]), (1, 0, t["e_rsS1a"]), (1, 768, t["e_rsS1b"])]
33	def run(k):
34	    t = k.t
35	    with section(k, "openelm_ffn") as s:
36	        s.act.eng.preload_act_table(Act.Silu)
37	        warm(s, 6, "e_ffn")
38	        paced(s, 6, "e_ffn")
39	        s.dve.did(s.dve.eng.memset(t["e_hid"][64:128, len(ROWS) - 1, :], 0.0))
40	        banks = Banks(s, "e_ffn")
41	        ready = up(s, banks)
42	        partial_sums(s, banks, lambda a, m: t["e_hid"][:, a, 128 * m:128 * m + 128], lambda a: t["e_wdn"][:, a, :], range(len(ROWS)), ready,
43	                     pieces(t), (s.act, s.dve, s.act))
44	        s.finished(s.pe, "ident", "e_hRa", "e_hRb", "e_wg", "e_wu", "e_wdn", "e_hid")
45	        s.finished(s.act, "e_sil", *k.pair)
46	        s.finished(s.dve, "e_sil", "e_hid", *k.pair)
47	def gather(k):
48	    all_gather(k, [(k.t["e_hR" + x][:], k.t["e_hS" + x][:].rearrange("p k n -> p (k n)")) for x in "ab"])
49	def exchange(k):
50	    t = k.t
51	    return around(k, pieces_to_owners([(t["e_rsRa"], [(0, t["e_rsS0"])]), (t["e_rsRb"], [(0, t["e_rsS1a"]), (768, t["e_rsS1b"])])]), stream="sums")
52	class Total:
53	    def __init__(self, s):
54	        t = s.k.t
55	        self.s, self.p = s, t.bank("q_intake", "sums")[:, 0:384]
56	        s.pe.eng.matmul(self.p, t["identf"][:, :], t["resid"][:, 0:384], start=True, stop=False)
57	    def take(self):
58	        t, pe = self.s.k.t, self.s.pe
59	        for m, name in enumerate(("e_rsRa", "e_rsRb")):
60	            for q in range(4):
61	                inst = pe.eng.matmul(self.p[32 * q:32 * q + 32, :], t["sumE"][:, m].rearrange("p e t -> p (e t)"), t[name][:, 384 * q:384 * q + 384], start=False, stop=m == 1)
62	        return self.s.act.take(pe, pe.did(inst), t["y1"][:], self.p)
~~~

up takes exactly 7 banks (6 for three pairs, 1 for the last row), so the ring of banks 0 to 6 never wraps inside up. Still open is the collective side: ten sems, unblocked final waits, and the sums stream directly after the siblings stream. Which rules does the library state on streams, barrier sems and block_collective?

~~~text
$ grep -rnE 'alternate_barrier_sems|block_collective|barrier_sem.*(raise|assert|reuse|stream)|len\(.*sems\).*(>|<)' lib/concourse
(library or docs, not printed)
~~~

The library grep did not settle how the sums collective follows the siblings one with unblocked waits; this stays open.

## Verdict

1. The change starts e_attn sums in hand_over and the q picked bank in e_ffn, moves e_hRa and e_hRb, cuts three h3 pieces, puts the second gather into the siblings collective and y0 into the sums one.
2. Resid: norm_turn copies it on dve (openelm/rows.py 15). The new pe.wait(dve) takes lane.n (order.py 13-17), so the early matmul follows. In intake, dve.wait(pe) covers total's count before resid is overwritten. Closed.
3. Banks: up takes 7, matching ring 0-6; bank 7 stays with picked, and the q_intake finishes now name every pair. Closed.
4. Bytes: e_hRa 127488+2048=129536 starts where kvR ends; q_wdn moves to e_rs, after e_ffn. e_hRb 141312+4096=145408 overlaps ckvR, whose pool reader is called before the collective. h3R ends at 148480, 152576, 156672; h3S ends at 141056. Closed against the sdxl and openelm tables; the constants table was not read.
5. Open: stream.go with behind and got, and next_gather with block=False. This weighs most. The gather of h3 still blocks, separate sems 8 and 9 serve the new gather, and its readers wait by acquire, so it likely holds.
6. No firing hazard was found.

Forecast: passes.

## The check

~~~text
tile_stack_sdxl_openelm_qwen317.py: 42 modules, 1955 lines
Relative error of output 0 in the simulator: 4.930e-03
Relative error of output 1 in the simulator: 6.193e-03
Relative error of output 2 in the simulator: 7.274e-03
1 passed
~~~

## What the pass rests on

The check passed, with relative errors of 4.930e-03, 6.193e-03 and 7.274e-03, which left the open collective question without a failure. This patch takes away the new dve.wait(pe) in src/qwen317/intake.py. Does anything else order total's read of resid before dve overwrites it?

In intake.run, ffn.total now issues its identf matmul, which reads resid columns 0 to 383, after rms_turn's last matmul m. The earlier dve.wait(pe, m) stops before it. The bare dve.wait(pe) raises dve's wait to total's count, so the tensor_copy into resid columns 0 to 511 follows that read. Without it, only the four q_hS copies stand between m and the overwrite on dve, and nothing that was read orders them against the PE matmul.

~~~diff
--- a/src/qwen317/intake.py
+++ b/src/qwen317/intake.py
@@ -22,7 +22,6 @@
             n = dve.did(dve.eng.tensor_copy(out[:, j], v[:, j, 0:96].rearrange("p (q n) -> p q n", q=3)[:, :, 0:16]))
         s.ready(dve, n, t["q_hS"])
         s.ready(s.act, ffn.total(s), t["y1"])
-        dve.wait(pe)
         dve.did(dve.eng.tensor_copy(t["resid"][:, 0:512], ps))
         s.finished(pe, *(t[x] for x in ("e_rsRa", "e_rsRb", "identf", "ident", "sumE", "pair4", "resid", "rows_bf", "diag", "ste")), *k.pair)
         s.finished(s.act, *(t[x] for x in ("squares", "ste", "epsc")), *k.pair)
~~~

Data race: the simulator's race detector should report a RaceCondition between total's PE matmul reading resid and the dve tensor_copy writing resid in section openelm_to_qwen; the build itself should succeed.

~~~text
tile_stack_sdxl_openelm_qwen317.py: 42 modules, 1954 lines
E   concourse.bass_interp.WorkerRaceCondition: Worker process crashed during simulation: 3 (exit code 1), 5 (exit code 1), 6 (exit code 1), 7 (exit code 1), 8 (exit code 1)
E   Worker 3 raised bass_rust.RaceCondition: Single-core race (core 2)
E   WRITE(timed_kernel/resid_131) without proper synchronization with prior op READ(timed_kernel/resid_131) which is PE instruction #1151, but this WRITE is only synchronized with PE instructions through #1150.
E   Prior Instruction I-6697 :  PE Matmult out=[dt.float32@pair0_set:[[1024, 128], [1, 384]]] in=[dt.float32@timed_kernel/resid_131_set:[[640, 128], [1, 384]], dt.float32@timed_kernel/identf_114_set:[[128, 128], [1, 128]]] start_tensor_calc=True stop_tensor_calc=False tile_size=(128, 128) tile_position=(0, 0)  layer=timed_kernel
E   Current Instruction I-6708 : DVE TensorCopy wait:S[DMAHOSTGEN0_88]>=128 out=[dt.float32@timed_kernel/resid_131_set:[[640, 128], [1, 512]]] in=[dt.float32@pair3_set+512:[[1024, 128], [1, 512]]]  update:S[lane_dve]++1 layer=timed_kernel
E   Prior READ AP: PhysicalAccessPattern(ap=[[640, 128], [1, 384]], offset=0, dtype=dt.float32, dynamic_ap_info=None, memref='timed_kernel/resid_131', memsetref='timed_kernel/resid_131_set', shape_register=None, bass_ap=None)
E   Current WRITE AP: PhysicalAccessPattern(ap=[[640, 128], [1, 512]], offset=0, dtype=dt.float32, dynamic_ap_info=None, memref='timed_kernel/resid_131', memsetref='timed_kernel/resid_131_set', shape_register=None, bass_ap=None)
E   Shadow view of prior READ:1386
E   Shadow view of current WRITE:2034
E   Prior Instruction Traceback:
E     File "test_sim_stack_sdxl_openelm_qwen317.py", line 1161, in test_tile_stack_sdxl_openelm_qwen317
E       _rtest()
E     File "test_sim_stack_sdxl_openelm_qwen317.py", line 867, in test_tile_stack_sdxl_openelm_qwen317
E       _ret = tile_stack_sdxl_openelm_qwen317_kernel(tc, ins, outs)
E     File "src/main.py:14, in tile_stack_sdxl_openelm_qwen317_kernel
E       schedule__run(common_kernel__Kernel(tc, ins, outs, schedule__STEPS))
E     File "src/schedule.py:60, in schedule__run
E       qwen317_intake__run(k)
E     File "src/qwen317/intake.py:24, in qwen317_intake__run
E       s.ready(s.act, openelm_ffn__total(s), t["y1"])
E     File "src/openelm/ffn.py:58, in openelm_ffn__total
E       pe.eng.matmul(p, t["identf"][:, :], t["resid"][:, 0:384], start=True, stop=False)
E   Current Instruction Traceback:
E     File "test_sim_stack_sdxl_openelm_qwen317.py", line 1161, in test_tile_stack_sdxl_openelm_qwen317
E       _rtest()
E     File "test_sim_stack_sdxl_openelm_qwen317.py", line 867, in test_tile_stack_sdxl_openelm_qwen317
E       _ret = tile_stack_sdxl_openelm_qwen317_kernel(tc, ins, outs)
E     File "src/main.py:14, in tile_stack_sdxl_openelm_qwen317_kernel
E       schedule__run(common_kernel__Kernel(tc, ins, outs, schedule__STEPS))
E     File "src/schedule.py:60, in schedule__run
E       qwen317_intake__run(k)
E     File "src/qwen317/intake.py:25, in qwen317_intake__run
E       dve.did(dve.eng.tensor_copy(t["resid"][:, 0:512], ps))
E   caused by RuntimeError: in instruction I-6708: OpDebugInfo(OpDebugInfoData { op_name: None, tensorizer_id: None, filename: Some("tile_stack_sdxl_openelm_qwen317.py"), lineno: Some(1238), bass_funcname: Some("qwen317_intake__run"), kernel_name: Some("test_tile_stack_sdxl_openelm_qwen317:timed_kernel"), 
E   (The other workers' errors are in this exception's `raised`, and on stderr.)
1 failed
~~~

## Why

In src/qwen317/intake.py the changed kernel calls ffn.total after rms_turn, so total's identf matmul reads resid columns 0 to 383 after the matmul counted as m. dve.wait(pe, m) stops short of that read; the added dve.wait(pe) takes lane.n, which includes total's count, before the tensor_copy writes resid columns 0 to 511. The changed kernel passed. With that wait removed, the detector reported RaceCondition on resid: the write was synchronized through PE instruction #1150, the read was #1151. The runs do not isolate the early e_attn sums, the seven-bank ring, the moved regions or the unblocked gather. Before the change and in the version that passed, dve's last wait on PE ahead of that overwrite reached a count issued after total's identf matmul; in the failing version it did not.

Read before the verdict: src/common/quarter.py:1-50, src/common/order.py:1-80, src/openelm/hand_over.py:1-50, src/openelm/rows.py:1-60, src/common/banks.py:1-60, src/openelm/plan.py:1-60, src/sdxl/plan.py:1-76, src/common/exchange.py:1-80, src/schedule.py:1-75, src/openelm/ffn.py:1-66.
